# Will this change to a Trainium2 kernel pass its check?

The kernel runs 3 model parts in a row (gemma, jetmoe, whisper) on the 8 cores of one Trainium2 chip. It is written with Tile and Bass and kept as a source tree under src/, which a build step joins into one file. The check builds it, runs it in the instruction-level simulator with the race detector on, and compares the outputs with a reference. The source before the change passes.

## The change

~~~diff
--- a/src/common/plan.py
+++ b/src/common/plan.py
@@ -17,8 +17,7 @@
 JETMOE = {
     "ring": (0, 90112),
     "hs_all": (90112, 11264),
-    "s_ahead": (106496, 512),
-    "mine2": (105472, 1024),
+    "mine1": (105472, 1024),
     "mine0": (159744, 1536),
     "xT": (110592, 16384),
     "recv": (126976, 8192),
@@ -50,9 +49,9 @@
     "w_gate_piped": (0, 2, 4), "w_up_piped": (1, 3, 5),
     "y2": (6, 5), "row_z": (0, 0, 0, 1), "sum_z": (7, 2, 7, 0),
 }
-DOWN_BANKS = ((0, 3), (3, 3), (6, 3), (9, 3), (12, 2), (14, 2))
+DOWN_BANKS = ((0, 3), (3, 3), (6, 3), (9, 1), (10, 3), (13, 3))
 CUT_BANKS = ({"vector": 0, "scalar": 1}, {"vector": 2, "scalar": 3}, {"vector": 4, "scalar": 5})
-AHEAD_BANKS = (((6, 0, 6, None),), ((7, 0, 2, None), (6, 2, 2, 0)), ((7, 0, 6, 1),))
+AHEAD_BANKS = ((6, "vector"), (7, "scalar"))
 WHISPER_BANKS = {
     "columns": 0, "qkv_rows": 1, "qkv_gb": (5, 7), "x_own": 6,
     "qk": 6, "v": 7, "qk_turned": 5, "qkc_turned": 7,
@@ -67,9 +66,9 @@
 KV_BANKS_BESIDE_SCORES = [6, 7]
 check_apart([JETMOE[r] for r in ("ws", "early", "late")], [GEMMA[r] for r in ("hid0", "h2", "wo")])
 check_apart([WHISPER["x"], *WHISPER_LOADED], DENSE.values())
-check_apart([JETMOE[r] for r in ("mine0", "mine2")], [*DENSE.values(), *(WHISPER[r] for r in WHISPER)])
-check_apart([JETMOE[r] for r in ("x", "ws", "rows", "keep", "s_ahead", "recv", "early", "hs_all")], DENSE.values())
+check_apart([JETMOE[r] for r in ("mine0", "mine1")], [*DENSE.values(), *(WHISPER[r] for r in WHISPER)])
+check_apart([JETMOE[r] for r in ("x", "ws", "rows", "keep", "recv", "early", "hs_all")], DENSE.values())
 check_apart([JETMOE["x"]], [WHISPER[r] for r in WHISPER])
-check_apart([JETMOE[r] for r in ("x", "ws", "rows", "keep", "s_ahead", "recv", "early")], WHISPER_EARLY.values())
+check_apart([JETMOE[r] for r in ("x", "ws", "rows", "keep", "recv", "early")], WHISPER_EARLY.values())
 assert GEMMA_Y == JETMOE["x"]
 
--- a/src/jetmoe/ahead.py
+++ b/src/jetmoe/ahead.py
@@ -1,7 +1,7 @@
-from src.common.base import ALU, I32, N_CORES, P, ts
+from src.common.base import ALU, BF16, I32, N_CORES, P, ts
 from src.common.evacuate import copy
-from src.common.matmul import accumulate
-from src.jetmoe.config import DSL, E, FIRST, NEXT_D, PARTS, REST, UA
+from src.common.matmul import accumulate, turn
+from src.jetmoe.config import AHEAD, DSL, E, FIRST, GROUPS, NEXT_D, REST, UA
 def make_spread(k):
     pool, at = k.nc.gpsimd, k.space.used["early"]
     index = k.tile("early", "row_index", [E + 1, P], I32)
@@ -33,6 +33,14 @@
         k.nc.vector.scalar_tensor_tensor(
             k.weigh_ahead[:, u, :], ps[:, 0, :], 16.0 * u, k.gate_of[:], ALU.is_equal, ALU.mult
         )
+def turn_rest(k, bank):
+    first, n = GROUPS[-1]
+    def products():
+        ps = k.bank(bank(), [AHEAD, n, P], BF16)
+        blocks = [k.ahead_cut[:, first + a, :] for a in range(n)]
+        k.last = turn(k.nc, [ps[:, a, :] for a in range(n)], blocks, k.const.ident)
+        return lambda: copy(k.nc, "scalar", k.ahead_send[1][:].rearrange("p (n c) -> p n c", c=P), ps[:])
+    return products
 def send_ahead(k, i):
     return k.ex.scatter(
         k.ahead_recv[i][:], k.ahead_send[i][:], "R (u r) (S f) -> S (R r) u f", sizes=dict(u=UA), announce=False
--- a/src/jetmoe/config.py
+++ b/src/jetmoe/config.py
@@ -29,20 +29,18 @@
 RING = 11
 UP_START = 10
 BLOCKS_BEFORE = 11
-GROUPS = ((0, 6), (6, 6), (12, 4))
+GROUPS = ((0, 6), (6, 4), (10, 6))
 N_GROUPS = len(GROUPS)
-PARTS = ((0, 6, 0), (6, 4, 1), (10, 6, 2))
 DOWN = (
-    [(r, 2, 0, 16) for r in range(0, 16, 2)]
-    + [(16, 3, 0, 6), (19, 3, 0, 6)]
-    + [(16, 3, 6, 6), (19, 3, 6, 6)]
-    + [(16, 3, 12, 4), (19, 2, 12, 4), (21, 1, 12, 4)]
+    [(r, 2, 0, 16) for r in range(0, 12, 2)]
+    + [(r, min(3, NF - r), 0, 10) for r in range(12, NF, 3)]
+    + [(12, 5, 10, 6), (17, 5, 10, 6)]
 )
 SPENT_FROM = len(DOWN) - RING
 RING_PARTS = (0, 2, 6, RING, 2 * N_PIECES + len(DOWN))
 BESIDE = dict(dmas=4, flight=6)
-COMPLETE = (9, 11, 14)
-SEND_BEHIND = COMPLETE[1]
+COMPLETE = (9, 9, 11)
+CUT_TIME = (8, 10)
 FSJ = FSL // 16
 DSL = D // N_CORES
 def group_columns(g):
--- a/src/jetmoe/down.py
+++ b/src/jetmoe/down.py
@@ -4,7 +4,7 @@
 from src.common.matmul import multiply_used, turn
 from src.common.plan import AHEAD_BANKS, CUT_BANKS, DOWN_BANKS
 from src.jetmoe.config import (
-    AHEAD, COMPLETE, DOWN, GROUPS, N_GROUPS, N_PIECES, NEXT_D, NF, PARTS, PER_BANK, SEND_BEHIND, SPENT_FROM, WIN,
+    AHEAD, COMPLETE, CUT_TIME, DOWN, GROUPS, N_GROUPS, N_PIECES, NF, PER_BANK, SPENT_FROM, WIN,
 )
 from src.jetmoe.plan import bank_view, block_place
 def down_place(blk):
@@ -20,19 +20,22 @@
     groups = [GROUPS[g] for g in range(N_GROUPS) if COMPLETE[g] == n]
     spans = [range(first - col, first - col + count) for first, count in groups] or [range(cols)]
     return [(a, c) for span in spans for a in range(rows) for c in span]
-def down_pieces(k, p, pieces):
+def down_pieces(k, p, pieces, between=()):
+    between, count = dict(between), 0
     seen = 0
     for n in pieces:
         row, _, col, cols = DOWN[n]
         piece = k.ring.take(k.nc.tensor, 2 * N_PIECES + n)
         order = down_order(n)
-        ends = {sum(GROUPS[g]) - 1: p.full[g] for g in range(N_GROUPS) if COMPLETE[g] == n}
+        ends = {sum(GROUPS[g]) - 1: p.full[g] for g in range(N_GROUPS - 1) if COMPLETE[g] == n}
         for a, c in order:
             fb, blk = row + a, col + c
             need = max(down_place(blk)[0], fb // PER_BANK) + 1
             if n <= COMPLETE[0] and need > seen:
                 k.nc.tensor.wait_ge(p.upped, need)
                 seen = need
+            between.pop(count, lambda: None)()
+            count += 1
             mm = down_matmul(k, piece[:, ts(a * cols + c, P)], fb, blk)
             sems = [ends[blk]] if fb == NF - 1 and blk in ends else []
             done = [p.spent] if n >= SPENT_FROM else [p.spent, k.ring.freed]
@@ -40,26 +43,22 @@
 def cut_ahead(k, p, g, name):
     nc, b = k.nc, CUT_BANKS[g][name]
     at, n = DOWN_BANKS[b]
-    getattr(nc, name).wait_ge(p.full[g], 1)
-    copy(nc, name, k.ahead_cut[:, at : at + n, :], bank_view(k.ps[b], n, width=AHEAD)).then_inc(p.ahead_cut, 1)
-def turn_ahead(k, p, i):
-    nc, (first, n, g) = k.nc, PARTS[i]
-    nc.tensor.wait_ge(p.ahead_cut, sum(len(CUT_BANKS[h]) for h in range(g + 1)))
-    for b, at, count, before in AHEAD_BANKS[i]:
-        if before is not None:
-            nc.tensor.wait_ge(p.ahead, ahead_banks(before))
-        rows = k.ps[b][0:AHEAD, :].bitcast(BF16)
-        blocks = [k.ahead_cut[:, first + at + a, :] for a in range(count)]
-        turn(nc, [rows[:, ts(a, P)] for a in range(count)], blocks, k.const.ident, raises=(p, [p.ahead_turned]))
-def ahead_banks(i):
-    return sum(len(banks) for banks in AHEAD_BANKS[: i + 1])
-def copy_ahead(k, p, i, n, name):
-    nc, (first, _, _) = k.nc, PARTS[i]
-    b, at, count, _ = AHEAD_BANKS[i][n]
-    getattr(nc, name).wait_ge(p.ahead_turned, ahead_banks(i - 1) + n + 1)
-    column = (first + at) * P
-    dst = k.ahead_send[0][:, column : column + count * P] if column < NEXT_D else k.ahead_send[1][:]
-    copy(nc, name, dst, k.ps[b][0:AHEAD, :].bitcast(BF16)[:, 0 : count * P]).then_inc(p.ahead, 1)
+    getattr(nc, name).wait_ge(*((p.spent, len(DOWN)) if g == N_GROUPS - 1 else (p.full[g], 1)))
+    last = copy(nc, name, k.ahead_cut[:, at : at + n, :], bank_view(k.ps[b], n, width=AHEAD))
+    if g < len(AHEAD_BANKS):
+        last.then_inc(p.ahead_cut[g], 1)
+def turn_ahead(k, p, g):
+    nc, (first, n) = k.nc, GROUPS[g]
+    nc.tensor.wait_ge(p.ahead_cut[g], len(CUT_BANKS[g]))
+    rows = k.ps[AHEAD_BANKS[g][0]][0:AHEAD, :].bitcast(BF16)
+    blocks = [k.ahead_cut[:, first + a, :] for a in range(n)]
+    turn(nc, [rows[:, ts(a, P)] for a in range(n)], blocks, k.const.ident, raises=(p, [p.ahead_turned]))
+def copy_ahead(k, p, g, name):
+    nc, (first, n), (b, engine) = k.nc, GROUPS[g], AHEAD_BANKS[g]
+    if name == engine:
+        getattr(nc, name).wait_ge(p.ahead_turned, g + 1)
+        dst = k.ahead_send[0][:, first * P : (first + n) * P]
+        copy(nc, name, dst, k.ps[b][0:AHEAD, :].bitcast(BF16)[:, 0 : n * P]).then_inc(p.ahead, 1)
 def cut_windows(k, p, g, name):
     nc, b = k.nc, CUT_BANKS[g][name]
     at, n = DOWN_BANKS[b]
@@ -68,34 +67,25 @@
         dst = k.yw[:, at : at + n, :, c, :]
         last = copy(nc, name, dst, src)
     last.then_inc(p.cut[g], 1)
-def cut_group(k, p, g, name, urgent=(), later=()):
-    cut_ahead(k, p, g, name)
-    for i, n in urgent:
-        copy_ahead(k, p, i, n, name)
-    cut_windows(k, p, g, name)
-    for i, n in later:
-        copy_ahead(k, p, i, n, name)
 def cut_done(k, p):
     done = {(p.cut[g], len(CUT_BANKS[g])): [k.ps[b] for b in CUT_BANKS[g].values()] for g in range(N_GROUPS)}
-    done[p.cut[N_GROUPS - 1], len(CUT_BANKS[N_GROUPS - 1])] += [k.yw, k.hid, k.const.ident]
-    done[p.ahead, ahead_banks(1)] = [k.ahead_send[0], k.ps[6]]
-    done[p.ahead, ahead_banks(2)] = [k.ahead_send[1], k.ahead_cut, k.ps[7]]
+    done[p.cut[N_GROUPS - 1], len(CUT_BANKS[N_GROUPS - 1])] += [k.yw, k.ahead_cut, k.hid, k.const.ident]
+    done[p.ahead, len(AHEAD_BANKS)] = [k.ahead_send[0], *(k.ps[b] for b, _ in AHEAD_BANKS)]
     for n in range(SPENT_FROM, len(DOWN)):
         done[p.spent, n + 1] = k.ring.holding(2 * N_PIECES + n, 2 * N_PIECES + n)
     return done
 def down_section(k, p):
     with k.sections.timed("down", cut_done(k, p)):
-        down_pieces(k, p, range(0, COMPLETE[0] + 2))
-        turn_ahead(k, p, 0)
-        down_pieces(k, p, range(COMPLETE[0] + 2, COMPLETE[1] + 2))
-        turn_ahead(k, p, 1)
-        down_pieces(k, p, range(COMPLETE[1] + 2, len(DOWN)))
-        turn_ahead(k, p, 2)
-        cut_group(k, p, 0, "vector")
-        cut_group(k, p, 1, "vector", urgent=[(1, 0)])
-        cut_group(k, p, 2, "vector")
-        cut_group(k, p, 0, "scalar", later=[(0, 0)])
-        cut_group(k, p, 1, "scalar", urgent=[(1, 1)])
-        cut_group(k, p, 2, "scalar", later=[(2, 0)])
-        k.nc.gpsimd.wait_ge(p.spent, SEND_BEHIND)
+        down_pieces(k, p, range(0, COMPLETE[0] + 1))
+        turns = {at: lambda g=g: turn_ahead(k, p, g) for g, at in enumerate(CUT_TIME)}
+        down_pieces(k, p, range(COMPLETE[0] + 1, len(DOWN)), turns)
+        for name in ("vector", "scalar"):
+            for g in (0, 1):
+                cut_ahead(k, p, g, name)
+            for g in (0, 1):
+                copy_ahead(k, p, g, name)
+            for g in (0, 1):
+                cut_windows(k, p, g, name)
+            cut_ahead(k, p, 2, name)
+            cut_windows(k, p, 2, name)
 
--- a/src/jetmoe/fallback.py
+++ b/src/jetmoe/fallback.py
@@ -5,7 +5,7 @@
 from src.common.constants import select
 from src.common.evacuate import scaled
 from src.common.exchange import gather_over_cores, sum_over_cores
-from src.common.matmul import accumulate, turn
+from src.common.matmul import turn
 from src.common.norms import rsqrt_by_root, square_sum
 from src.common.plan import DENSE
 from src.jetmoe.config import (
@@ -37,6 +37,7 @@
     nc.tensor.matmul(place[:], k.over[:], k.const.ones[0:n, 0:1], start=True, stop=True)
     k.flag = k.tile("keep", "flag", [1, 1], I32)
     nc.vector.tensor_copy(k.flag[:], place[:])
+    k.overflows = nc.values_load(k.flag[:], min_val=0, max_val=(N_CORES + 2) * E)
 class Scratch:
     def __init__(self, k):
         tile = Space(k.program.arena, "dense", DENSE, {}).tile
@@ -81,25 +82,31 @@
     dve.memset(s.eps[:], EPS)
     rsqrt_by_root(nc, s.rstd[:], s.std[:], s.ssq[:], 1.0 / D, s.eps[:])
     dve.tensor_scalar(s.h[:], s.x[:], s.rstd[:], None, ALU.mult)
-    for j in range(ND):
-        turned = s.ps[j % 2][:].bitcast(BF16)[:, 0:P]
-        turn(nc, [turned], [s.h[:].rearrange("p (q j) -> p j q", j=ND)[:, j, :]], k.const.ident)
-        scaled(nc, "vector", s.hT[:, j, :], turned, k.gT[:, j : j + 1])
+    with k.tc.For_i(0, ND, 1) as j:
+        turned, one = s.ps[0][:].bitcast(BF16)[:, 0:P], bass.ds(j, 1)
+        block = s.h[:].rearrange("p (q j) -> p j q", j=ND)[:, one, :].rearrange("p o q -> p (o q)")
+        turn(nc, [turned], [block], k.const.ident)
+        scaled(nc, "vector", s.hT[:, one, :].rearrange("p o t -> p (o t)"), turned, k.gT[:, one])
+def add_product(k, ps, lhsT, rhs):
+    k.nc.tensor.matmul(ps, lhsT, rhs, start=False, stop=True, skip_group_check=True)
+def row_of(ap, n):
+    return ap[:, bass.ds(n, 1), :].rearrange("p o c -> p (o c)")
 def project(k, s):
-    nc, n = k.nc, 2
+    nc, n, weights = k.nc, 2, []
+    places = {(m, i): s.ps[2 + 2 * m + i][:, 0:P] for m in range(2) for i in range(n)}
     with k.tc.For_i(0, NF // n, 1) as f:
         for m, name in enumerate(("w_gate", "w_up")):
             v = k.ins[name][:, :, :].rearrange("o (p j) f -> p (o j) f", p=P)
-            w = s.w[:, ts(m, ND * n * P)].rearrange("p (j f) -> p j f", j=ND)
-            k.stream.aside(nc.gpsimd, [(w, v[:, :, bass.ds(f * (n * P), n * P)])])
-            for i in range(n):
-                ps = s.ps[2 + 2 * m + i][:, 0:P]
-                accumulate(nc, ps, [(w[:, j, ts(i, P)], s.hT[:, j, :]) for j in range(ND)])
-                if m == 0:
-                    nc.scalar.activation(s.act[:, ts(i, P)], ps, ACTF.Silu)
-                else:
-                    hid = s.hid[:, bass.ds(f * n + i, 1), :].rearrange("p f t -> p (f t)")
-                    nc.vector.tensor_tensor(hid, ps, s.act[:, ts(i, P)], ALU.mult)
+            weights.append(s.w[:, ts(m, ND * n * P)].rearrange("p (j f) -> p j f", j=ND))
+            k.stream.aside(nc.gpsimd, [(weights[m], v[:, :, bass.ds(f * (n * P), n * P)])])
+        for ps in places.values():
+            nc.vector.memset(ps, 0.0)
+        with k.tc.For_i(0, ND, 1) as j:
+            for (m, i), ps in places.items():
+                add_product(k, ps, row_of(weights[m], j)[:, ts(i, P)], row_of(s.hT[:], j))
+        for i in range(n):
+            nc.scalar.activation(s.act[:, ts(i, P)], places[0, i], ACTF.Silu)
+            nc.vector.tensor_tensor(row_of(s.hid[:], f * n + i), places[1, i], s.act[:, ts(i, P)], ALU.mult)
 def project_down(k, s, part, tokens):
     nc, n = k.nc, 512
     with k.tc.For_i(0, D // n, 1) as c:
@@ -108,7 +115,9 @@
         w = s.w[:].rearrange("p (f d) -> p f d", f=NF)
         k.stream.aside(nc.gpsimd, [(w, v[:, :, cols])])
         ps = s.ps[6][:]
-        accumulate(nc, ps, [(s.hid[:, f, :], w[:, f, :]) for f in range(NF)])
+        nc.vector.memset(ps, 0.0)
+        with k.tc.For_i(0, NF, 1) as f:
+            add_product(k, ps, row_of(s.hid[:], f), row_of(w, f))
         nc.vector.tensor_scalar(s.rows[:], ps, s.weight[:], None, ALU.mult)
         k.stream.aside(nc.gpsimd, [(part[tokens, cols], s.rows[:])])
 def add_shared(k, s, part, rank, move):
--- a/src/jetmoe/order.py
+++ b/src/jetmoe/order.py
@@ -6,7 +6,8 @@
 from src.common.plan import JETMOE
 from src.common.program import Layer
 from src.jetmoe.ahead import (
-    collect_ahead, fill_table, make_spread, send_ahead, send_shared, sum_ahead, turned_pairs, weigh_ahead,
+    collect_ahead, fill_table, make_spread, send_ahead, send_shared, sum_ahead, turn_rest,
+    turned_pairs, weigh_ahead,
 )
 from src.jetmoe.combine import collect, send_rows, store, sum_rows, turn_rows
 from src.jetmoe.config import BLOCKS_BEFORE, D, E, N_GROUPS, ND, OWN, TB
@@ -113,10 +114,8 @@
     k.tc.mark_branch_hint_location("overflow", "LikelyTaken")
     k.ahead_sent = [send_ahead(k, 0)]
     k.ex.settle()
-    return k.nc.gpsimd.nop()
 def fallback(k):
-    flag = k.nc.values_load(k.flag[:], min_val=0, max_val=(N_CORES + 2) * E)
-    with k.tc.If(flag > 0, preferred_fallthrough_block=True, label="overflow"):
+    with k.tc.If(k.overflows > 0, preferred_fallthrough_block=True, label="overflow"):
         recompute_dense(k)
 def handed(k, m, tokens):
     return turned_pairs(k, m, tokens)
@@ -127,6 +126,7 @@
 def others(k, background, bank):
     steps, rows = {}, {}
     def send_rest():
+        background.settle()
         k.ahead_sent.append(send_ahead(k, 1))
     def send(g):
         background.settle()
@@ -144,6 +144,7 @@
     for g in range(N_GROUPS):
         steps[f"turn{g}"] = lambda g=g: background.play(turn_rows(k, g, bank))
         steps[f"send{g}"], steps[f"add{g}"] = (lambda g=g: send(g)), (lambda g=g: add(g))
+    steps["turn_rest"] = lambda: background.play([turn_rest(k, bank)])
     steps.update(send_rest=send_rest, send_shared=send_shared_rows, add_ahead=add_ahead, done=k.ex.settle)
     return dict(steps, open_root=lambda: open_root(k))
 def collections(k):
--- a/src/jetmoe/plan.py
+++ b/src/jetmoe/plan.py
@@ -6,7 +6,7 @@
     AHEAD, CAP, D, DSL, E, FIRST, FSJ, FSL, group_width, N_BANKS, N_GROUPS, ND, NEXT_D, NF, OWN, PIECE, REST, RING,
     STRIDE, T, TB, UA,
 )
-MINE1 = 16384
+MINE2 = 16384
 AHEAD_AT = 1920
 KEEP_JUNK = 16384
 RECV_AT = 18368
@@ -40,11 +40,12 @@
     k.ahead_out = k.tile("keep", "ahead_out", [P, DSL], at=WEIGH_AT + 2 * UA * P + 2 * DSL)
     lay("hs_all", hs_all=[P, FSJ, T])
     k.yw = k.tile("hs_all", "yw", [P, ND, 2, N_CORES, 16], at=0)
-    lay("s_ahead", s_ahead=[P, DSL])
+    k.s_ahead = k.tile("keep", "s_ahead", [P, DSL], at=WEIGH_AT + 2 * UA * P + 4 * DSL)
+    k.pair = k.tile("keep", "pair", [2 * OWN, OWN], at=WEIGH_AT + 2 * UA * P + 6 * DSL)
     k.y_recv = [k.tile("recv", f"y_recv{g}", [P, 2, group_width(g)]) for g in groups]
     k.mine = [
         k.tile(region, f"mine{g}", [OWN, group_width(g)], at=at)
-        for g, (region, at) in enumerate((("mine0", 0), ("x", MINE1), ("mine2", 0)))
+        for g, (region, at) in enumerate((("mine0", 0), ("mine1", 0), ("x", MINE2)))
     ]
     k.ps = [k.bank(i, [P, 512]) for i in range(N_BANKS)]
     k.pipe = Pipeline(k)
@@ -56,9 +57,9 @@
     def __init__(self, k):
         super().__init__()
         alloc = k.tc.alloc_semaphore
-        for name in ("blocks", "gated", "upped", "filled", "taken", "ahead_cut", "ahead_turned"):
+        for name in ("blocks", "gated", "upped", "filled", "taken", "ahead_turned"):
             setattr(self, name, alloc(name))
-        self.full = [alloc(f"full{g}") for g in range(N_GROUPS)]
+        self.full, self.ahead_cut = ([alloc(f"{n}{g}") for g in range(N_GROUPS - 1)] for n in ("full", "ahead_cut"))
         steps = k.sections.listed("step", 6 + N_GROUPS)
         self.started, self.tile3, self.summed, self.sent, self.spent, self.ahead, *self.cut = steps
 
--- a/src/jetmoe/route.py
+++ b/src/jetmoe/route.py
@@ -7,7 +7,7 @@
     return columns.rearrange("p (b i) -> p i b", b=OTHERS)
 def make_constants(k):
     pool = k.nc.gpsimd
-    k.space.lay(k, "early", lower=[P, P], before=[P, E + 1], pair=[2 * OWN, OWN])
+    k.space.lay(k, "early", lower=[P, P], before=[P, E + 1])
     less_than(pool, k.lower[:], 1)
     less_than(pool, k.before[:, 0:E], ROWS)
     pool.memset(k.before[:, E : E + 1], 1.0)
--- a/src/schedule.py
+++ b/src/schedule.py
@@ -49,8 +49,7 @@
 def jetmoe_to_whisper(j, w):
     whisper.load(w)
     w.others = jetmoe.others(j, w.background, w.next_bank)
-    left = jetmoe.send_first(j)
-    whisper.beside_sends(w, left)
+    jetmoe.send_first(j)
     jetmoe.fallback(j)
     whisper.open_exchange(w)
     whisper.take_input(w, j.ex, partial(jetmoe.handed, j), lambda: jetmoe.announce_ahead(j))
--- a/src/whisper/loads.py
+++ b/src/whisper/loads.py
@@ -35,13 +35,10 @@
     w_cq = whole(k.w_cq, runs(ins["w_cq"], NK))
     k.stream.load("whisper_x", [*first, *w_qkv])
     k.stream.load("whisper_rows", rest)
-    k.k_loads = [mem[0], *halves(k.w_ck, wck)]
-    k.next_loads = [mem[1], mem[2], *w_o, mem[3], w_cq, mem[4], mem[5]]
+    k.k_loads = [mem[0], *halves(k.w_ck, wck), mem[1], *w_o, mem[2], mem[3], w_cq, mem[4], mem[5]]
     k.v_loads = halves(k.w_cv, wcv)
 def load_k(k, after):
-    k.stream.load("whisper_k", k.k_loads, after=after)
-def load_next(k, after):
-    k.stream.load("whisper_next", k.next_loads, after=after, flight=IN_FLIGHT)
+    k.stream.load("whisper_k", k.k_loads, after=after, flight=IN_FLIGHT)
 def load_late(k, after):
     ins = k.ins
     k.space.lay(k, "late", w_up=[P, NK, UP], w_down=(NM, [P, D]))
--- a/src/whisper/order.py
+++ b/src/whisper/order.py
@@ -13,7 +13,7 @@
 from src.whisper.cross_query import (
     cross_q, cross_q_products, cross_q_tiles, cross_qc_tile, fold_cq, spread_cq, swap_cq,
 )
-from src.whisper.loads import load_input, load_k, load_last, load_late, load_next, own_gain
+from src.whisper.loads import load_input, load_k, load_last, load_late, own_gain
 from src.whisper.mlp import exchange_partials, final_residual, fold_up, gather_output, mlp, reduce_columns
 from src.whisper.plan import input_tiles, remote_tiles
 from src.whisper.project import co_projection, input_columns, o_projection, residual
@@ -42,75 +42,70 @@
     constants(k)
     k.remote = remote_tiles(k)
     k.background = Background(k, kv_units(k), conflicts)
-def beside_sends(k, left):
-    for g in range(3):
-        k.others[f"turn{g}"]()
-    k.background.settle()
-    load_k(k, left)
 def open_exchange(k):
     k.ex = Exchange(k.net, [tile[:] for tile in k.remote], sends=19, lanes=1, stream="whisper", tally=True)
 def take_input(k, exchange, summands, announce):
+    warm = partial(keep_warm, k)
     k.nc.scalar.preload_act_table_set("natural_log_exp_and_others")
     x = input_columns(k, exchange, summands, announce)
     run(x, 1)
     k.lnA, out = feature_columns(k, k.rowsA, k.early_tile, "lnA", "columns")
     out()
+    warm(2, 1)
     run(x)
-    k.others["send_shared"]()
-    k.others["send0"]()
     for i in range(3):
         fold_qkv(k, i)
     k.fold_qkv.split()
-    k.background.run("T00 T01 k_bias K00a K01a")
-    spread_qkv(k)
-    k.background.run("K00b K01b")
+    warm(2, 1)
 def self_attention(k):
     run, warm, others = k.background.run, partial(keep_warm, k), k.others
     project_qkv(k, 0)
     project_qkv(k, 1)
-    load_next(k, k.mark["x"])
+    load_k(k, k.mark["x"])
+    spread_qkv(k)
     more_constants(k)
     evacuate_qk(k)
     swap_c(k)
-    others["send1"]()
     project_qkv(k, 2)
-    run("T10")
+    others["turn0"]()
     self_transposes(k)
-    run("T11")
+    others["turn1"]()
     self_scores(k, 0)
     self_scores(k, 1)
     evacuate_v(k)
-    run("T20 K10 K11 T21")
+    others["turn2"]()
+    run("T00 T01 k_bias K00 K01")
     self_softmax(k, 0)
     self_softmax(k, 1)
     self_mix_transpose(k, (0, 1))
-    run("M0")
+    run("T10 T11")
     self_mix(k, (0, 1))
     gather_mixO(k)
-    run("K20")
+    run("T20 K10")
     self_transposes_c(k)
-    run("K21")
+    run("K11 T21")
     self_scores(k, 2)
     self_softmax(k, 2)
-    run("T30 T31")
+    run("M0 K20")
     self_mix_transpose(k, (2,))
-    warm(1, 4)
+    run("K21")
     self_mix(k, (2,))
     gather_mixC(k)
+    others["turn_rest"]()
     others["open_root"]()
-    others["send_rest"]()
-    others["send2"]()
+    others["send_shared"]()
+    others["send0"]()
 def self_output(k):
     run, others = k.background.run, k.others
     row_tables(k)
     late_constants(k)
-    run("own T40 K30 K31 T41 T50 K40 K41 T51")
+    run("own T30 T31 T40 K30 K31 T41")
     k.background.settle()
     k.res1 = residual(k, k.xb, 4, 0, "res1")
-    o_projection(k, lambda: run("M2"), lambda: run("norms"))
-    run("K50 K51 M4 v_bias")
+    o_projection(k, lambda: run("K40"), lambda: run("norms"))
+    others["send1"]()
+    run("T50 K41 M2 T51 v_bias K50 K51 M4")
     fold_cq(k)
-    others["add_ahead"]()
 def value(k, f):
     k.background.run("V%d0 V%d1" % (f, f))
     k.background.settle()
@@ -120,8 +115,9 @@
     bg.settle()
     swap_k(k, 0, 4)
     swap_k(k, 4, 6)
+    others["send_rest"]()
+    others["send2"]()
     others["done"]()
-    drip(k, 1)
     cross_q_products(k)
     load_late(k, k.mark["cq"])
     spread_cq(k)
@@ -136,23 +132,21 @@
     cross_scores(k, 0)
     cross_qc_tile(k)
     cross_softmax(k, 0)
-    others["add1"]()
-    others["add2"]()
     run("V10 V11")
     bg.settle()
     swap_v(k, 0, 2)
-    drip(k, 2)
     cross_scores(k, 1)
     value(k, 2)
-    drip(k, 2)
     cross_softmax(k, 1)
     k.nc.scalar.preload_act_table_set("gelu_apprx_tanh_and_others")
     value(k, 3)
-    drip(k, 2)
+    others["add1"]()
     value(k, 4)
-    drip(k, 1)
+    others["add_ahead"]()
     cross_norm(k, 0)
+    others["add2"]()
     value(k, 5)
+    drip(k, 4)
 def cross_mixing(k):
     for g in range(2):
         for j in range(2):
@@ -165,14 +159,13 @@
     cross_mix(k, [(0, 5), (1, 5)], last=True)
     cross_out(k)
     gather_cmix(k)
-    drip(k, 1)
+    drip(k, 6)
 def cross_output(k, stores):
     warm = partial(keep_warm, k)
     warm(6, 6)
     fold_up(k, (0, 1, 2))
     co_projection(k, lambda: warm(2, 3))
     fold_up(k, (3, 4))
-    drip(k, 1)
     assert not k.drips
     load_last(k, k.mark["x2s"])
     k.background.loads += stores()
~~~

## Review

The diff replaces the region mine2 at offset 105472 by mine1, drops the s_ahead region at 106496, and leaves the other JETMOE regions in src/common/plan.py. Which regions, in bytes, surround 105472 to 106496 in that file, and what do the placement checks there compare?

~~~text
$ cat -n src/common/plan.py | sed -n '1,76p'
1	from src.common.arena import check_apart
2	CONST = (210688, 1568)
3	GEMMA = {
4	    "h2": (0, 18432),
5	    "hid0": (18432, 18432),
6	    "hid1": (36864, 18432),
7	    "hid2": (55296, 18432),
8	    "hid3": (73728, 18432),
9	    "wo": (92160, 9216),
10	    "wr": (101376, 9216),
11	    "w0": (110592, 24576),
12	    "w1": (135168, 24576),
13	    "w2": (159744, 24576),
14	    "keep": (184320, 26368),
15	}
16	GEMMA_Y = (162176, 18432)
17	JETMOE = {
18	    "ring": (0, 90112),
19	    "hs_all": (90112, 11264),
20	    "s_ahead": (106496, 512),
21	    "mine2": (105472, 1024),
22	    "mine0": (159744, 1536),
23	    "xT": (110592, 16384),
24	    "recv": (126976, 8192),
25	    "rows": (135168, 8064),
26	    "ws": (143232, 11264),
27	    "early": (154496, 5248),
28	    "x": (162176, 18432),
29	    "late": (180608, 3712),
30	    "keep": (184320, 23808),
31	}
32	DENSE = {"w": (0, 24576), "hid": (110592, 11264), "x": (65728, 16384)}
33	WHISPER_LOADED = [(32768, 32960), (86208, 3904)]
34	WHISPER = {
35	    "remote": (0, 32768),
36	    "first": (32768, 57344),
37	    "memT": (90112, 15360),
38	    "late": (106496, 28672),
39	    "wide": (143232, 15744),
40	    "work": (180608, 22080),
41	    "x": (208128, 2560),
42	    "gain": (212256, 32),
43	}
44	WHISPER_EARLY = {"early": (110592, 16384)}
45	GEMMA_BANKS = {
46	    "xT": (0, 1, 6), "rot": 7, "k": 2, "v": 3, "q": (4, 5),
47	    "scores": 6, "turned": 1, "mix": 7,
48	    "gain": (2, 3), "y": (2, 3), "row_y": 1, "row_x": 1, "sum_y": 0, "sum_x": 6, "x1T": 0, "r2": 6,
49	    "w_gate": (4, 2), "w_up": (5, 3),
50	    "w_gate_piped": (0, 2, 4), "w_up_piped": (1, 3, 5),
51	    "y2": (6, 5), "row_z": (0, 0, 0, 1), "sum_z": (7, 2, 7, 0),
52	}
53	DOWN_BANKS = ((0, 3), (3, 3), (6, 3), (9, 3), (12, 2), (14, 2))
54	CUT_BANKS = ({"vector": 0, "scalar": 1}, {"vector": 2, "scalar": 3}, {"vector": 4, "scalar": 5})
55	AHEAD_BANKS = (((6, 0, 6, None),), ((7, 0, 2, None), (6, 2, 2, 0)), ((7, 0, 6, 1),))
56	WHISPER_BANKS = {
57	    "columns": 0, "qkv_rows": 1, "qkv_gb": (5, 7), "x_own": 6,
58	    "qk": 6, "v": 7, "qk_turned": 5, "qkc_turned": 7,
59	    "self_scores": (6, 5, 7), "self_P": 6, "self_mix": 5,
60	    "project": (5, 6), "gram": 7,
61	    "memT": (0, 1),
62	    "cq_rows": 0, "cq_gb": 5, "cq": 7, "cq_turned": 7, "cqc": 5,
63	    "scores": (0, 3), "P": (0, 1, 3, 4), "norm": 0, "mix": 2, "mix_c": 5,
64	    "up_gb": 4, "x2_turned": 7, "up": (0, 1, 2, 3, 4), "ln3": 6, "down": (7, 5, 0), "reduce": 4,
65	}
66	KV_BANKS = [2, 3, 4]
67	KV_BANKS_BESIDE_SCORES = [6, 7]
68	check_apart([JETMOE[r] for r in ("ws", "early", "late")], [GEMMA[r] for r in ("hid0", "h2", "wo")])
69	check_apart([WHISPER["x"], *WHISPER_LOADED], DENSE.values())
70	check_apart([JETMOE[r] for r in ("mine0", "mine2")], [*DENSE.values(), *(WHISPER[r] for r in WHISPER)])
71	check_apart([JETMOE[r] for r in ("x", "ws", "rows", "keep", "s_ahead", "recv", "early", "hs_all")], DENSE.values())
72	check_apart([JETMOE["x"]], [WHISPER[r] for r in WHISPER])
73	check_apart([JETMOE[r] for r in ("x", "ws", "rows", "keep", "s_ahead", "recv", "early")], WHISPER_EARLY.values())
74	assert GEMMA_Y == JETMOE["x"]
~~~

Region memT ends at 90112+15360=105472 and late starts at 106496, so mine1 has 1024 bytes that no WHISPER region shares; keep (from 184320) overlaps work, which ends at 180608+22080=202688. In src/jetmoe/plan.py, named by the diff, who else lies in keep, where the change places s_ahead and pair?

~~~text
$ cat -n src/jetmoe/plan.py | sed -n '1,80p'
1	from functools import partial
2	from src.common.base import F32, N_CORES, P
3	from src.common.sections import Signals
4	from src.common.stream import Ring
5	from src.jetmoe.config import (
6	    AHEAD, CAP, D, DSL, E, FIRST, FSJ, FSL, group_width, N_BANKS, N_GROUPS, ND, NEXT_D, NF, OWN, PIECE, REST, RING,
7	    STRIDE, T, TB, UA,
8	)
9	MINE1 = 16384
10	AHEAD_AT = 1920
11	KEEP_JUNK = 16384
12	RECV_AT = 18368
13	WEIGH_AT = 20832
14	def place_tiles(k):
15	    lay, groups = partial(k.space.lay, k), range(N_GROUPS)
16	    lay("xT", xT=[P, ND, T])
17	    lay("ws", ws=[P, 2, ND, FSL])
18	    k.free("xT", "ws")
19	    lay("x", F32, sg=[P, NF, CAP])
20	    k.free("x")
21	    lay("x", y=[P, TB, D])
22	    lay("xT", hid=[P, NF, CAP])
23	    k.y_send = [k.tile("ws", f"y_send{g}", [P, 2, group_width(g)]) for g in groups]
24	    lay("rows", hT=[P, ND, CAP], hsT=[P, 2, T], hs_last=[P, FSL])
25	    lay("keep", wsd=[P, FSJ, DSL])
26	    lay("keep", F32, sg_s=[P, FSL], sg_last=[P, FSL])
27	    lay("keep", hs=(2, [P, FSL]), s_send=[P, TB, DSL], sx=[P, D])
28	    k.junk = k.tile("keep", "junk", [P, D], at=KEEP_JUNK)
29	    lay("early", gates=[P, TB, E])
30	    k.ring = Ring(k.tc, [k.tile("ring", f"ring{i}", [P, PIECE]) for i in range(RING)])
31	    at = AHEAD_AT
32	    k.ahead_cut = k.tile("rows", "ahead_cut", [P, ND, AHEAD], at=at)
33	    at += 2 * ND * AHEAD
34	    k.ahead_send = [k.tile("rows", "ahead0", [AHEAD, NEXT_D], at=at)]
35	    k.ahead_send += [k.tile("rows", "ahead1", [AHEAD, D - NEXT_D], at=at + 2 * NEXT_D)]
36	    k.ahead_recv = [k.tile("keep", "ahead_recv0", [P, UA, FIRST], at=RECV_AT)]
37	    k.ahead_recv += [k.tile("keep", "ahead_recv1", [P, UA, REST], at=RECV_AT + 2 * UA * FIRST)]
38	    k.weigh_ahead = k.tile("keep", "weigh_ahead", [P, UA, P], at=WEIGH_AT)
39	    k.x_ahead = k.tile("keep", "x_ahead", [P, DSL], at=WEIGH_AT + 2 * UA * P)
40	    k.ahead_out = k.tile("keep", "ahead_out", [P, DSL], at=WEIGH_AT + 2 * UA * P + 2 * DSL)
41	    lay("hs_all", hs_all=[P, FSJ, T])
42	    k.yw = k.tile("hs_all", "yw", [P, ND, 2, N_CORES, 16], at=0)
43	    lay("s_ahead", s_ahead=[P, DSL])
44	    k.y_recv = [k.tile("recv", f"y_recv{g}", [P, 2, group_width(g)]) for g in groups]
45	    k.mine = [
46	        k.tile(region, f"mine{g}", [OWN, group_width(g)], at=at)
47	        for g, (region, at) in enumerate((("mine0", 0), ("x", MINE1), ("mine2", 0)))
48	    ]
49	    k.ps = [k.bank(i, [P, 512]) for i in range(N_BANKS)]
50	    k.pipe = Pipeline(k)
51	def block_place(bank, slot):
52	    return bank[:, slot * STRIDE : slot * STRIDE + CAP]
53	def bank_view(bank, n, at=0, width=CAP):
54	    return bank[:, 0 : n * STRIDE].rearrange("p (a s) -> p a s", s=STRIDE)[:, :, at : at + width]
55	class Pipeline(Signals):
56	    def __init__(self, k):
57	        super().__init__()
58	        alloc = k.tc.alloc_semaphore
59	        for name in ("blocks", "gated", "upped", "filled", "taken", "ahead_cut", "ahead_turned"):
60	            setattr(self, name, alloc(name))
61	        self.full = [alloc(f"full{g}") for g in range(N_GROUPS)]
62	        steps = k.sections.listed("step", 6 + N_GROUPS)
63	        self.started, self.tile3, self.summed, self.sent, self.spent, self.ahead, *self.cut = steps
~~~

Tiles weigh_ahead, x_ahead and ahead_out lie in keep from WEIGH_AT 20832, and the change sets s_ahead and pair behind them; those lines do not show every resident of keep. Which lines in src/jetmoe place tiles in keep, or touch s_ahead, pair, mine, y_recv, ahead_recv or ahead_sent?

~~~text
$ grep -rnE '"keep"|s_ahead|\bpair\b|k\.mine\b|y_recv|ahead_recv|ahead_sent|x_ahead|ahead_out' src/jetmoe
src/jetmoe/dispatch.py:12:        k.mean_square, k.rstd = (k.tile("keep", n, [P, TB], F32) for n in ("mean_square", "rstd"))
src/jetmoe/dispatch.py:38:    hi = k.tile("keep", "rs_hi", [P, TB])
src/jetmoe/dispatch.py:39:    lo = k.tile("keep", "rs_lo", [P, TB])
src/jetmoe/dispatch.py:47:    k.slot_rstd = k.tile("keep", "slot_rstd", [P, CAP], F32)
src/jetmoe/owners.py:26:    k.starts = k.tile("keep", "starts", [1, E + 1], I32)
src/jetmoe/owners.py:42:    k.mask_own = k.tile("keep", "mask_own", [OWN, E])
src/jetmoe/owners.py:45:    k.own_pos = k.tile("keep", "own_pos", [OWN, 2, E], F32)
src/jetmoe/owners.py:50:    ext = k.tile("keep", "ext", [OWN, E], F32)
src/jetmoe/owners.py:52:    loc = k.tile("keep", "loc", [OWN, E], F32)
src/jetmoe/owners.py:54:    r1 = k.tile("keep", "r1", [OWN, E], F32)
src/jetmoe/owners.py:56:    weight = k.tile("keep", "weight", [OWN, E], F32)
src/jetmoe/owners.py:58:    k.q = k.tile("keep", "q", [OWN, 2, E, 16])
src/jetmoe/owners.py:66:    k.weigh = k.tile("keep", "weigh", [P, 2, OWN])
src/jetmoe/fallback.py:16:    k.groups = k.tile("keep", "groups", [P, 2, n])
src/jetmoe/fallback.py:23:    k.limit = k.tile("keep", "limit", [n, 1], F32)
src/jetmoe/fallback.py:29:    over = k.tile("keep", "over", [n, E + 1], F32)
src/jetmoe/fallback.py:32:    k.over = k.tile("keep", "over16", [n, 1])
src/jetmoe/fallback.py:38:    k.flag = k.tile("keep", "flag", [1, 1], I32)
src/jetmoe/fallback.py:65:    move([(own[:, :], k.sx[OWN : 2 * OWN, :]), (ahead[:, :], k.x_ahead[:])])
src/jetmoe/fallback.py:125:    dve.tensor_tensor(columns, columns, k.x_ahead[:], ALU.add)
src/jetmoe/fallback.py:148:    dve.tensor_copy(k.x_ahead[:], columns)
src/jetmoe/fallback.py:153:    for nothing in (k.s_ahead, k.s_send, k.weigh, k.weigh_ahead):
src/jetmoe/route.py:10:    k.space.lay(k, "early", lower=[P, P], before=[P, E + 1], pair=[2 * OWN, OWN])
src/jetmoe/route.py:14:    pool.memset(k.pair[:], 0.0)
src/jetmoe/route.py:16:        select(pool, by_tile(k.pair[:]), ALU.not_equal, 1.0, -half, 1, (-OTHERS, -1))
src/jetmoe/order.py:81:    remote = [k.hs_all, k.s_ahead, *k.ahead_recv, *k.y_recv]
src/jetmoe/order.py:83:    k.ex = Exchange(k.net, remote, sends=2 + 2 + len(k.ahead_recv) + N_GROUPS + len(more), lanes=4)
src/jetmoe/order.py:114:    k.ahead_sent = [send_ahead(k, 0)]
src/jetmoe/order.py:124:    k.ex.announce(k.ahead_sent[0])
src/jetmoe/order.py:130:        k.ahead_sent.append(send_ahead(k, 1))
src/jetmoe/order.py:142:        k.ex.announce(k.ahead_sent[1])
src/jetmoe/plan.py:25:    lay("keep", wsd=[P, FSJ, DSL])
src/jetmoe/plan.py:26:    lay("keep", F32, sg_s=[P, FSL], sg_last=[P, FSL])
src/jetmoe/plan.py:27:    lay("keep", hs=(2, [P, FSL]), s_send=[P, TB, DSL], sx=[P, D])
src/jetmoe/plan.py:28:    k.junk = k.tile("keep", "junk", [P, D], at=KEEP_JUNK)
src/jetmoe/plan.py:36:    k.ahead_recv = [k.tile("keep", "ahead_recv0", [P, UA, FIRST], at=RECV_AT)]
src/jetmoe/plan.py:37:    k.ahead_recv += [k.tile("keep", "ahead_recv1", [P, UA, REST], at=RECV_AT + 2 * UA * FIRST)]
src/jetmoe/plan.py:38:    k.weigh_ahead = k.tile("keep", "weigh_ahead", [P, UA, P], at=WEIGH_AT)
src/jetmoe/plan.py:39:    k.x_ahead = k.tile("keep", "x_ahead", [P, DSL], at=WEIGH_AT + 2 * UA * P)
src/jetmoe/plan.py:40:    k.ahead_out = k.tile("keep", "ahead_out", [P, DSL], at=WEIGH_AT + 2 * UA * P + 2 * DSL)
(61 lines in all)
~~~

The listing shows many small keep tiles without an offset, and s_ahead among the Exchange remotes at src/jetmoe/order.py line 81, the file holding send_rest of the diff. In what order does that file send, announce and collect?

~~~text
$ cat -n src/jetmoe/order.py | sed -n '72,151p'
72	    sum_squares(k, 1)
73	    norm_scales(k, 0)
74	    gather_tile(k, 3)
75	    for b in (2, 3):
76	        sum_squares(k, b)
77	    for h in range(2):
78	        transpose_half(k, 3, h, "vector")
79	    norm_scales(k, 1)
80	def connect(k, more):
81	    remote = [k.hs_all, k.s_ahead, *k.ahead_recv, *k.y_recv]
82	    remote = [k.sx[0:OWN, :], *(tile[:] for tile in remote), *more]
83	    k.ex = Exchange(k.net, remote, sends=2 + 2 + len(k.ahead_recv) + N_GROUPS + len(more), lanes=4)
84	def before_routed(k):
85	    shared_products(k, 0)
86	    hs = [shared_activate(k, 0)]
87	    shared_products(k, 1)
88	    slot_scales_prepare(k)
89	    slot_scales(k)
90	    hs.append(shared_activate(k, 1))
91	    evacuate_gathered(k, (ND - 1,))
92	    shared_products(k, 2)
93	    shared_turn(k, 0, hs[0])
94	    evacuate_gathered(k, range(0, 4))
95	    shared_turn(k, 1, hs[1])
96	    hs.append(shared_activate(k, 2))
97	    evacuate_gathered(k, range(4, BLOCKS_BEFORE))
98	    shared_products(k, 3)
99	    shared_turn(k, 2, hs[2])
100	def routed(k):
101	    p = k.pipe
102	    keep_own_rows(k)
103	    gate_section(k, p)
104	    sent = shared_gather_send(k)
105	    load_window_starts(k)
106	    up_start_section(k, p)
107	    for arrival in sent:
108	        k.ex.announce(arrival)
109	    up_section(k, p)
110	    k.ex.announce(send_shared(k))
111	    down_section(k, p)
112	def send_first(k):
113	    k.tc.mark_branch_hint_location("overflow", "LikelyTaken")
114	    k.ahead_sent = [send_ahead(k, 0)]
115	    k.ex.settle()
116	    return k.nc.gpsimd.nop()
117	def fallback(k):
118	    flag = k.nc.values_load(k.flag[:], min_val=0, max_val=(N_CORES + 2) * E)
119	    with k.tc.If(flag > 0, preferred_fallthrough_block=True, label="overflow"):
120	        recompute_dense(k)
121	def handed(k, m, tokens):
122	    return turned_pairs(k, m, tokens)
123	def announce_ahead(k):
124	    k.ex.announce(k.ahead_sent[0])
125	def open_root(k):
126	    k.ex_root = Exchange(k.net, [k.y[:]], sends=N_GROUPS * (TB - 1) + 1, lanes=1, stream="root")
127	def others(k, background, bank):
128	    steps, rows = {}, {}
129	    def send_rest():
130	        k.ahead_sent.append(send_ahead(k, 1))
131	    def send(g):
132	        background.settle()
133	        rows[g] = send_rows(k, g)
134	    def send_shared_rows():
135	        rows["shared"] = shared_rows_exchange(k)
136	    def add(g):
137	        if g == 0:
138	            k.ex.announce(rows["shared"])
139	        k.ex.announce(rows[g])
140	        background.play(sum_rows(k, g, bank))
141	    def add_ahead():
142	        k.ex.announce(k.ahead_sent[1])
143	        background.play(sum_ahead(k, bank))
144	    for g in range(N_GROUPS):
145	        steps[f"turn{g}"] = lambda g=g: background.play(turn_rows(k, g, bank))
146	        steps[f"send{g}"], steps[f"add{g}"] = (lambda g=g: send(g)), (lambda g=g: add(g))
147	    steps.update(send_rest=send_rest, send_shared=send_shared_rows, add_ahead=add_ahead, done=k.ex.settle)
148	    return dict(steps, open_root=lambda: open_root(k))
149	def collections(k):
150	    parts = [lambda g=g, b=b: collect(k, g, b) for g in range(N_GROUPS) for b in range(1, TB)]
151	    return [lambda: collect_ahead(k), *parts]
~~~

src/jetmoe/ahead.py is in the diff, where turn_rest fills ahead_send[1]. How do send_ahead, sum_ahead and collect_ahead read s_ahead, ahead_recv and the banks?

~~~text
$ cat -n src/jetmoe/ahead.py | sed -n '1,75p'
1	from src.common.base import ALU, I32, N_CORES, P, ts
2	from src.common.evacuate import copy
3	from src.common.matmul import accumulate
4	from src.jetmoe.config import DSL, E, FIRST, NEXT_D, PARTS, REST, UA
5	def make_spread(k):
6	    pool, at = k.nc.gpsimd, k.space.used["early"]
7	    index = k.tile("early", "row_index", [E + 1, P], I32)
8	    k.gate_of = k.tile("early", "gate_of", [P, P], at=at)
9	    pool.iota(index[:].rearrange("p (e r) -> p e r", e=E), pattern=[[0, E], [1, P // E]], base=0, channel_multiplier=0)
10	    k.spread = k.tile("early", "spread", [E + 1, P])
11	    pool.tensor_scalar(k.spread[:], index[:], -1.0, None, ALU.mult)
12	    block = k.spread[0:E, :]
13	    pool.memset(block, 1.0)
14	    pool.affine_select(
15	        out=block, in_=block, pattern=[[1, P]], compare_op=ALU.is_ge, fill=0.0, base=0, channel_multiplier=-(P // E)
16	    )
17	    pool.affine_select(
18	        out=block, in_=block, pattern=[[-1, P]], compare_op=ALU.is_ge, fill=0.0, base=P // E - 1,
19	        channel_multiplier=P // E,
20	    )
21	def fill_table(k):
22	    k.table = k.tile("late", "table", [E + 1, 2, P])
23	    for n, (name, last) in enumerate((("slots", 1.0), ("gates", 0.0))):
24	        k.nc.vector.memset(k.table[:, n, :], last)
25	        k.nc.vector.tensor_copy(k.table[0:E, n, :], k.routing[name])
26	def weigh_ahead(k):
27	    ps = k.bank(4, [P, 2, P])
28	    k.nc.tensor.matmul(
29	        ps[:].rearrange("p a t -> p (a t)"), k.spread[:], k.table[:].rearrange("p a t -> p (a t)"), start=True, stop=True
30	    )
31	    copy(k.nc, "vector", k.gate_of[:], ps[:, 1, :])
32	    for u in range(UA):
33	        k.nc.vector.scalar_tensor_tensor(
34	            k.weigh_ahead[:, u, :], ps[:, 0, :], 16.0 * u, k.gate_of[:], ALU.is_equal, ALU.mult
35	        )
36	def send_ahead(k, i):
37	    return k.ex.scatter(
38	        k.ahead_recv[i][:], k.ahead_send[i][:], "R (u r) (S f) -> S (R r) u f", sizes=dict(u=UA), announce=False
39	    )
40	def split_columns(rank):
41	    lo, hi, parts = rank * DSL, (rank + 1) * DSL, []
42	    for owner in range(N_CORES):
43	        for first, n, at in ((owner * FIRST, FIRST, 0), (NEXT_D + owner * REST, REST, FIRST)):
44	            a, b = max(lo, first), min(hi, first + n)
45	            if a < b:
46	                parts.append((owner, slice(a - first + at, b - first + at), slice(a - lo, b - lo)))
47	    return parts
48	SPLIT_ENGINES = {
49	    (0, 0): 4, (0, 1): 4, (1, 1): 2, (1, 2): 4, (1, 3): 2, (2, 3): 4, (2, 4): 4, (3, 4): 2, (3, 5): 4, (3, 6): 2,
50	    (4, 6): 4, (4, 7): 4, (5, 0): 4, (5, 1): 2, (5, 2): 2, (6, 2): 2, (6, 3): 2, (6, 4): 2, (6, 5): 2, (7, 5): 2,
51	    (7, 6): 2, (7, 7): 4,
52	}
53	def send_shared(k):
54	    def moves(rank):
55	        return [(to, [(k.s_ahead[:, there], k.s_send[:, 0, here])]) for to, there, here in split_columns(rank)]
56	    return k.ex.route(moves, SPLIT_ENGINES, [k.s_ahead[:]])
57	def turned_pairs(k, m, tokens):
58	    ident = k.const.ident[0:tokens, 0:tokens]
59	    here = [(of[0:tokens, m:FIRST:2], ident) for of in (k.x_ahead, k.s_ahead)]
60	    return here, [(k.ahead_recv[0][:, u, m::2], k.weigh_ahead[:, u, 0:tokens]) for u in range(UA)]
61	def sum_ahead(k, bank):
62	    def unit(i):
63	        def products():
64	            at, n = (0, FIRST) if i == 0 else (FIRST, REST)
65	            ps = k.bank(bank(), [P, n])
66	            pairs = [(k.const.ident[:], of[:, at : at + n]) for of in (k.x_ahead, k.s_ahead)]
67	            pairs += [(k.weigh_ahead[:, u, :], k.ahead_recv[i][:, u, :]) for u in range(UA)]
68	            k.last = accumulate(k.nc, ps[:], pairs)
69	            return lambda: copy(k.nc, "scalar", k.ahead_out[:, at : at + n], ps[:])
70	        return products
71	    return [unit(i) for i in range(2)]
72	def collect_ahead(k):
73	    def pieces(rank):
74	        return [
75	            (k.y[:, 0, ts(rank, FIRST)], k.ahead_out[:, 0:FIRST]),
~~~

The old s_ahead in late was summed by add_ahead before load_late; the new order sums later, from keep, and pair joins keep. The hazards are room in keep, y_recv or mine under late loads, the replacement of full2 by p.spent, cyclic waits at the turns, and a late ahead_send[1]. How do Space.tile and lay assign offsets?

~~~text
$ grep -rnE 'class Space|def tile\(|def lay\(|def free\(|used\[|def check_apart|^KEEP|^AHEAD|^UA|^FIRST|^REST|^NEXT_D|^OWN|^CAP|^STRIDE|^P =|^E,|^E =|^SEND|^PER_BANK|^WIN|^T\b|^TB|^D\b|^DSL' src
src/jetmoe/config.py:2:T = 512
src/jetmoe/config.py:3:TB = T // P
src/jetmoe/config.py:4:D = 2048
src/jetmoe/config.py:5:NEXT_D = 1280
src/jetmoe/config.py:7:E = 8
src/jetmoe/config.py:14:FIRST, REST = NEXT_D // N_CORES, (D - NEXT_D) // N_CORES
src/jetmoe/config.py:15:AHEAD = 64
src/jetmoe/config.py:16:UA = AHEAD // 16
src/jetmoe/config.py:19:OWN = OTHERS * ROWS
src/jetmoe/config.py:20:CAP = 168
src/jetmoe/config.py:21:WIN = 32
src/jetmoe/config.py:22:STRIDE = 170
src/jetmoe/config.py:23:PER_BANK = 3
src/jetmoe/config.py:45:SEND_BEHIND = COMPLETE[1]
src/jetmoe/config.py:47:DSL = D // N_CORES
src/jetmoe/plan.py:10:AHEAD_AT = 1920
src/jetmoe/plan.py:11:KEEP_JUNK = 16384
src/jetmoe/ahead.py:6:    pool, at = k.nc.gpsimd, k.space.used["early"]
src/whisper/config.py:2:T = 96
src/whisper/config.py:3:D = 1280
src/gemma/config.py:2:T = 512
src/gemma/config.py:4:D = 2304
src/gemma/config.py:13:CAP = 50.0
src/common/base.py:8:P = 128
src/common/arena.py:9:def check_apart(one, other):
src/common/arena.py:24:class Space:
src/common/arena.py:32:    def tile(self, region, name, shape, dtype=BF16, at=None):
src/common/arena.py:36:            at = self.used[region]
src/common/arena.py:37:            self.used[region] += need
src/common/arena.py:40:    def lay(self, owner, region, dtype=BF16, **shapes):
src/common/arena.py:47:    def free(self, *regions):
src/common/arena.py:49:            self.used[region] = 0
src/common/plan.py:55:AHEAD_BANKS = (((6, 0, 6, None),), ((7, 0, 2, None), (6, 2, 2, 0)), ((7, 0, 6, 1),))
~~~

The diff of src/jetmoe/ahead.py shows turn_rest taking the last group, by the diff of src/jetmoe/config.py six blocks from block 10, through a background bank. The diff puts add_ahead behind load_late and moves add1 and add2, which stood behind it already, further back. Where in src are load_late, load_k and mark, and do those lines show the releases?

~~~text
$ grep -rnE 'load_late|load_last|load_k|\.mark\b|def drip|def settle|def play|def announce|def holding|def timed|def listed|\bp\.spent|ahead_turned|ahead_cut|p\.full' src
src/jetmoe/down.py:29:        ends = {sum(GROUPS[g]) - 1: p.full[g] for g in range(N_GROUPS) if COMPLETE[g] == n}
src/jetmoe/down.py:38:            done = [p.spent] if n >= SPENT_FROM else [p.spent, k.ring.freed]
src/jetmoe/down.py:43:    getattr(nc, name).wait_ge(p.full[g], 1)
src/jetmoe/down.py:44:    copy(nc, name, k.ahead_cut[:, at : at + n, :], bank_view(k.ps[b], n, width=AHEAD)).then_inc(p.ahead_cut, 1)
src/jetmoe/down.py:47:    nc.tensor.wait_ge(p.ahead_cut, sum(len(CUT_BANKS[h]) for h in range(g + 1)))
src/jetmoe/down.py:52:        blocks = [k.ahead_cut[:, first + at + a, :] for a in range(count)]
src/jetmoe/down.py:53:        turn(nc, [rows[:, ts(a, P)] for a in range(count)], blocks, k.const.ident, raises=(p, [p.ahead_turned]))
src/jetmoe/down.py:59:    getattr(nc, name).wait_ge(p.ahead_turned, ahead_banks(i - 1) + n + 1)
src/jetmoe/down.py:82:    done[p.ahead, ahead_banks(2)] = [k.ahead_send[1], k.ahead_cut, k.ps[7]]
src/jetmoe/down.py:84:        done[p.spent, n + 1] = k.ring.holding(2 * N_PIECES + n, 2 * N_PIECES + n)
src/jetmoe/down.py:100:        k.nc.gpsimd.wait_ge(p.spent, SEND_BEHIND)
src/jetmoe/order.py:123:def announce_ahead(k):
src/jetmoe/plan.py:32:    k.ahead_cut = k.tile("rows", "ahead_cut", [P, ND, AHEAD], at=at)
src/jetmoe/plan.py:59:        for name in ("blocks", "gated", "upped", "filled", "taken", "ahead_cut", "ahead_turned"):
src/whisper/mlp.py:96:            summed.append(s.mark(last, 0, [k.hid, k.w_down[-1], *dn] if b == 2 else ()))
src/whisper/mlp.py:100:            s.mark(copy(nc, engine, k.y3[:, lo:hi, :], dn[b][:]), n, [k.y3, dn[b]])
src/whisper/mlp.py:114:    unordered(k.tc, own, k.mark["cleared"], "ordered through rstd")
src/whisper/order.py:16:from src.whisper.loads import load_input, load_k, load_last, load_late, load_next, own_gain
src/whisper/order.py:31:        self.mark = {}
src/whisper/order.py:34:def drip(k, n=1):
src/whisper/order.py:49:    load_k(k, left)
src/whisper/order.py:71:    load_next(k, k.mark["x"])
src/whisper/order.py:126:    load_late(k, k.mark["cq"])
src/whisper/order.py:177:    load_last(k, k.mark["x2s"])
src/whisper/order.py:179:    k.background.load_rest(k.mark["x2s"])
src/whisper/project.py:58:    k.mark.setdefault("o", last)
src/whisper/project.py:71:    k.mark[name + "s"] = k.ex.last_send
src/whisper/vectors.py:30:    k.mark["cleared"] = k.nc.gpsimd.memset(k.OUT[:], 0.0)
src/whisper/self_attn.py:20:    k.mark.setdefault("x", last)
src/whisper/cross_query.py:15:    k.mark["cq"] = accumulate(k.nc, k.cq_ps[:], [(k.X1[:, a, :], k.w_cq[:, a, :]) for a in range(NK)])
src/whisper/loads.py:41:def load_k(k, after):
src/whisper/loads.py:45:def load_late(k, after):
src/whisper/loads.py:58:def load_last(k, after):
src/gemma/mlp.py:36:            multiplied.append(s.mark(last, pe, read if multiplied else ()))
src/gemma/mlp.py:39:        s.wait(nc.scalar, s.mark(scaled_gate, dve, [ps["w_gate"]]))
src/gemma/mlp.py:41:        activated = s.mark(activation, act, [gate])
src/gemma/mlp.py:44:        s.wait(nc.vector, activated, s.mark(scaled_up, dve, [ps["w_up"], k.r2]))
src/gemma/mlp.py:46:        s.mark(hidden, dve, [gelu, up, h])
src/common/sections.py:4:    def listed(self, kind, n):
src/common/sections.py:11:    def timed(self, name, done):
(48 lines in all)
~~~

The last two greps did not show the releases; they put Space.tile at src/common/arena.py line 32, advancing used at lines 36 to 37, and load_late at src/whisper/loads.py line 45. Region recv begins at 126976, inside late. Which late tiles overlie y_recv, and what orders their loads after the adds?

~~~text
$ cat -n src/whisper/loads.py | sed -n '10,68p'
10	    qkv = [k.b_qkv], [(k.b_qkv[:, ts(n, CW)], row(k.ins["b_" + s][:])) for n, s in enumerate("qkv")]
11	    first = [rows(k.rowsA, "g_a b_a"), qkv]
12	    rest = [rows(k.b_ck, "b_ck"), rows(k.rowsB, "g_c b_c g_m b_m"), rows(k.rowsO, "b_o b_co b_down")]
13	    return first, [*rest, rows(k.b_cv, "b_cv"), rows(k.b_cq, "b_cq"), rows(k.b_up, "b_up")]
14	def own_gain(k):
15	    k.own_g = k.tile("gain", "own_g", [CW // 2, 2])
16	    mine = k.ins["g_a"][bass.ds(k.program.rank("scalar") * CW, CW)]
17	    k.stream.aside(k.nc.scalar, [(k.own_g[:], mine.rearrange("(q m) -> q m", m=2))])
18	def load_input(k):
19	    ins = k.ins
20	    heads, own = (2, [P, 5, 320]), [P, NK, CW]
21	    first, rest = vectors(k)
22	    k.space.lay(k, "first", w_qkv=(3, own), w_ck=heads, mem=(NF, [P, D]), w_oO=[P, NC, CW], w_oC=[P, 2, CW])
23	    k.space.lay(k, "first", w_cq=own, w_cv=heads)
24	    k.space.lay(k, "wide", w_coO=[P, NC, CW], w_coC=[64, 4, CW])
25	    memr = tiles_of(ins["mem"])
26	    wck, wcv = runs(ins["w_ck"], NK), runs(ins["w_cv"], NK)
27	    wo = ins["w_o"][:, :].rearrange("(i r) c -> r i c", r=320)
28	    mem = [whole(k.mem[f], memr[:, f]) for f in range(NF)]
29	    def halves(tiles, src):
30	        return [whole(t, src[:, 5 * n : 5 * n + 5]) for n, t in enumerate(tiles)]
31	    w_qkv = [whole(w, runs(ins["w_" + s], NK)) for w, s in zip(k.w_qkv, "qkv")]
32	    mid = ins["w_o"][:, :].rearrange("(i r) c -> i r c", r=320)[:, 128:192].rearrange("i (s q) c -> i s (q c)", q=2)
33	    w_o = [([k.w_oO], [(k.w_oO[:, 0::2], wo[0:128]), (k.w_oO[:, 1::2], wo[192:320])])]
34	    w_o += [([k.w_oC], [(k.w_oC[:].rearrange("p q c -> p (q c)"), mid)])]
35	    w_cq = whole(k.w_cq, runs(ins["w_cq"], NK))
36	    k.stream.load("whisper_x", [*first, *w_qkv])
37	    k.stream.load("whisper_rows", rest)
38	    k.k_loads = [mem[0], *halves(k.w_ck, wck)]
39	    k.next_loads = [mem[1], mem[2], *w_o, mem[3], w_cq, mem[4], mem[5]]
40	    k.v_loads = halves(k.w_cv, wcv)
41	def load_k(k, after):
42	    k.stream.load("whisper_k", k.k_loads, after=after)
43	def load_next(k, after):
44	    k.stream.load("whisper_next", k.next_loads, after=after, flight=IN_FLIGHT)
45	def load_late(k, after):
46	    ins = k.ins
47	    k.space.lay(k, "late", w_up=[P, NK, UP], w_down=(NM, [P, D]))
48	    wco = ins["w_co"][:, :].rearrange("(i r) c -> r i c", r=320)
49	    wup = runs(ins["w_up"], NK)
50	    wdown = ins["w_down"][:, :].rearrange("(p m) c -> p m c", m=NM)
51	    wd = [whole(w, wdown[:, m]) for m, w in enumerate(k.w_down)]
52	    k.last_loads = wd[LAST:]
53	    loads = [
54	        *k.v_loads, ([k.w_coO], [(k.w_coO[:, 0::2], wco[0:128]), (k.w_coO[:, 1::2], wco[192:320])]), whole(k.w_coC, wco[128:192]),
55	        in_steps(k.w_up, wup, 2), *wd[:LAST],
56	    ]
57	    k.stream.load("whisper_late", loads, after=after, flight=LATE_IN_FLIGHT)
58	def load_last(k, after):
59	    k.stream.load("whisper_last", k.last_loads, after=after)
~~~

Lines 47 to 57 lay w_up and w_down in late and defer w_down from LAST on to load_last; add1 and add2 stood behind load_late before the change already. How large is LAST, and where are the units K00 (formerly K00a and K00b) built?

~~~text
$ grep -rnE '^(LAST|NM|UP|NK)\b|LAST, |def kv_units|def conflicts|K[%{]|K0|class Background|values_load|class Exchange|lanes\b|k\.pair|[^_]make_constants\(|place_tiles\(|"add0"|routing_limit|\.overflows|def check_over|def turn_rows|over16' src
src/jetmoe/owners.py:20:    k.pairs = k.tile("early", "mine_total", [P, 2])
src/jetmoe/owners.py:21:    pool.tensor_copy(k.pairs[:], sums[:, 0:2])
src/jetmoe/owners.py:30:    _, k.start_of = k.nc.values_load_multi_w_load_instructions(
src/jetmoe/owners.py:35:    _, (k.n_slots,) = k.nc.values_load_multi_w_load_instructions(
src/jetmoe/fallback.py:32:    k.over = k.tile("keep", "over16", [n, 1])
src/jetmoe/route.py:8:def make_constants(k):
src/jetmoe/route.py:14:    pool.memset(k.pair[:], 0.0)
src/jetmoe/route.py:16:        select(pool, by_tile(k.pair[:]), ALU.not_equal, 1.0, -half, 1, (-OTHERS, -1))
src/jetmoe/route.py:43:        starts=[(k.pairs[:, 0:1], k.before[:]), (k.pairs[:, 1:2], ones[:, 0 : E + 1])],
src/jetmoe/order.py:31:    place_tiles(k)
src/jetmoe/order.py:34:    make_constants(k)
src/jetmoe/order.py:83:    k.ex = Exchange(k.net, remote, sends=2 + 2 + len(k.ahead_recv) + N_GROUPS + len(more), lanes=4)
src/jetmoe/order.py:118:    flag = k.nc.values_load(k.flag[:], min_val=0, max_val=(N_CORES + 2) * E)
src/jetmoe/order.py:126:    k.ex_root = Exchange(k.net, [k.y[:]], sends=N_GROUPS * (TB - 1) + 1, lanes=1, stream="root")
src/jetmoe/plan.py:14:def place_tiles(k):
src/jetmoe/combine.py:5:def turn_rows(k, g, bank):
src/jetmoe/combine.py:25:            sx = k.sx[0 : k.pair.shape[0], :][:, first * P + cols.start : first * P + cols.stop]
src/jetmoe/combine.py:26:            ps = k.bank(bank(), [k.pair.shape[1], cols.stop - cols.start])
src/jetmoe/combine.py:27:            pairs = [(k.pair[:], sx)] + [(k.weigh[:, u, :], k.y_recv[g][:, u, cols]) for u in range(2)]
src/whisper/cross_kv.py:8:def conflicts(pending, name):
src/whisper/cross_kv.py:10:def kv_units(k):
src/whisper/cross_kv.py:81:                units[f"K{f}{n}{part}"] = unit
src/whisper/config.py:4:NK = 10
src/whisper/config.py:9:UP = 640
src/whisper/config.py:10:NM = 5
src/whisper/config.py:16:LAST = 3
src/whisper/order.py:51:    k.ex = Exchange(k.net, [tile[:] for tile in k.remote], sends=19, lanes=1, stream="whisper", tally=True)
src/whisper/order.py:64:    k.background.run("T00 T01 k_bias K00a K01a")
src/whisper/order.py:66:    k.background.run("K00b K01b")
src/whisper/order.py:131:    others["add0"]()
src/whisper/loads.py:4:from src.whisper.config import CW, D, IN_FLIGHT, LAST, LATE_IN_FLIGHT, NC, NF, NK, NM, UP
src/gemma/order.py:26:    place_tiles(k)
src/gemma/order.py:28:    k.ex = Exchange(k.net, [tile[:] for tile in early], sends=24, lanes=6, stream="early")
src/gemma/order.py:117:    k.ex_hid = Exchange(k.net, [tile[:] for tile in (*k.hid.values(), k.rows["z"])], sends=16, lanes=7, stream="hid")
src/gemma/order.py:147:    k.ex_out = Exchange(k.net, [tile[:] for tile in (*k.y_all, k.zg_all)], sends=5, lanes=5, stream="out")
src/gemma/plan.py:5:def place_tiles(k):
src/common/steps.py:17:class Background:
src/common/exchange.py:14:class Exchange:
src/common/exchange.py:15:    def __init__(self, net, buffers, sends, lanes, stream=None, tally=False):
src/common/exchange.py:17:        self.block = net.block(buffers, sends + lanes, stream)
(44 lines in all)
~~~

LAST is 3: w_down[0..2] start at 106496+10*640*2=119296 and end at 119296+3*1280*2=126976, where recv begins, so load_late stays off y_recv. Line 81 of src/whisper/cross_kv.py names units K{f}{n}{part}. Does that file, unchanged, still make K00, and from which mem and w_ck halves?

~~~text
$ cat -n src/whisper/cross_kv.py | sed -n '8,87p'
8	def conflicts(pending, name):
9	    return pending[0] == "T" and name[0] != "T" and pending[1] == name[1]
10	def kv_units(k):
11	    nc = k.nc
12	    k.space.lay(k, "memT", memT=[P, NK, HF])
13	    k.space.lay(k, "remote", kn=[P, 2 * HF], kco=[P, HF], vn=[P, NF, 320])
14	    k.space.lay(k, "remote", F32, b_ckf=[P, 3])
15	    k.kv_banks = list(KV_BANKS)
16	    def bank():
17	        k.kv_banks.append(k.kv_banks.pop(0))
18	        return k.kv_banks[-1]
19	    k.next_bank = bank
20	    def frames(f):
21	        return slice(128 * f, 128 * f + 128)
22	    def transpose(f, half):
23	        def unit():
24	            pt = k.bank("memT", [P, 5, 128], BF16, turn=half)
25	            blocks = [k.mem[f][:, 5 * half + a :: NK] for a in range(5)]
26	            k.last = turn(nc, [pt[:, a, :] for a in range(5)], blocks, k.const.ident)
27	            dst = k.memT[:, 5 * half : 5 * half + 5, frames(f)]
28	            return lambda: copy(nc, "scalar" if half or f in ON_ACT else "vector", dst, pt[:])
29	        return unit
30	    def k_heads(f, n):
31	        cell = {}
32	        dst, bias = k.kn[:, HF * n + 128 * f : HF * n + 128 * f + 128], k.b_ckf[:, n : n + 1]
33	        cols = slice(192 * n, 192 * n + 128)
34	        def multiply(half):
35	            pairs = [(k.w_ck[half][:, a, cols], k.memT[:, 5 * half + a, frames(f)]) for a in range(5)]
36	            k.last = accumulate(nc, cell["ps"][:], pairs, start=half == 0, stop=half == 1)
37	        def first():
38	            cell["ps"] = k.bank(bank(), [P, 128])
39	            multiply(0)
40	        def second():
41	            multiply(1)
42	            return lambda: shifted(nc, "scalar" if n or f in ON_ACT else "vector", dst, cell["ps"][:], bias)
43	        def whole():
44	            first()
45	            return second()
46	        return first, second, whole
47	    def k_middle(f):
48	        def unit():
49	            ps = k.bank(bank(), [P, 128])
50	            for a in range(NK):
51	                for b in range(2):
52	                    nc.tensor.matmul(
53	                        ps[ts(b, 64), :], lhsT=k.w_ck[a // 5][:, a % 5, 128:192], rhs=k.memT[:, a, frames(f + b)],
54	                        start=a == 0, stop=a == NK - 1,
55	                    )
56	            def out():
57	                for b in range(2):
58	                    shifted(nc, "scalar", k.kco[0:64, frames(f + b)], ps[ts(b, 64), :], k.b_ckf[ts(b, 64), 2:3])
59	            return out
60	        return unit
61	    def v_frames(f):
62	        cell = {}
63	        def multiply(half):
64	            pairs = [(k.memT[:, 5 * half + a, frames(f)], k.w_cv[half][:, a, :]) for a in range(5)]
65	            k.last = accumulate(nc, cell["ps"][:], pairs, start=half == 0, stop=half == 1)
66	        def first():
67	            cell["ps"] = k.bank(bank(), [P, 320])
68	            multiply(0)
69	        def second():
70	            ps = cell["ps"]
71	            multiply(1)
72	            return lambda: nc.vector.tensor_tensor(out=k.vn[:, f, :], in0=ps[:], in1=k.b_cvb[:], op=ALU.add)
73	        return [first, second]
74	    k_bias, norms, own, v_bias = vector_units(k, bank)
75	    units = dict(k_bias=k_bias, norms=norms, own=own, v_bias=v_bias)
76	    for f in range(NF):
77	        v = v_frames(f)
78	        for n in range(2):
79	            units[f"T{f}{n}"] = transpose(f, n)
80	            for part, unit in zip(("a", "b", ""), k_heads(f, n)):
81	                units[f"K{f}{n}{part}"] = unit
82	            units[f"V{f}{n}"] = v[n]
83	        if f % 2 == 0:
84	            units[f"M{f}"] = k_middle(f)
85	    return units
86	def swap_k(k, lo, hi):
87	    at = slice(128 * lo, 128 * hi)
~~~

The part "" at lines 80 to 81 keeps K00, and turn2 still precedes T00, so memT follows the reads of yw. The delayed sends read s_send and y_send, and the delayed adds sx and weigh, in keep and ws, which work and wide overlap. Which whisper tiles lie in work and wide?

~~~text
$ grep -rnE '"work"|"wide"|space\.free|k\.free\(|early_tile|work_tile|def (lay|free|tile)\b' src/whisper
src/whisper/cross_attn.py:11:        k.c_mx, k.c_nm = (k.tile("work", n, [120, 2], F32) for n in ("c_mx", "c_nm"))
src/whisper/cross_attn.py:12:        k.c_sum = k.tile("work", "c_sum", [120, 3], F32)
src/whisper/cross_attn.py:13:        k.PT = k.tile("wide", "PT", [P, 12, 240])
src/whisper/cross_attn.py:26:    k.P.append(k.tile("wide", f"P{j}", [120, 2 * HF]))
src/whisper/cross_attn.py:49:        k.c_rl = k.tile("work", "c_rl", [120, 2], F32)
src/whisper/cross_attn.py:50:        k.c_R = k.tile("work", "c_R", [120, 2, T])
src/whisper/cross_attn.py:51:        k.c_RC = k.tile("work", "c_RC", [120, TC])
src/whisper/cross_attn.py:64:    k.norm = k.tile("work", "norm", [P, T + TC], F32)
src/whisper/cross_attn.py:84:    k.cmixO = k.tile("work", "cmixO", [P, T])
src/whisper/cross_attn.py:85:    k.cmixC = k.tile("work", "cmixC", [64, TC])
src/whisper/mlp.py:15:        k.upGB = k.tile("work", "upGB", [P, NM, 2], F32)
src/whisper/mlp.py:21:    k.res3 = k.tile("work", "res3", [T, CW], F32)
src/whisper/mlp.py:27:    bc = k.tile("work", "ln3_bc", [P, 2, T], F32)
src/whisper/mlp.py:28:    dg = k.tile("work", "ln3_dg", [T, 2, 2, T])
src/whisper/mlp.py:29:    k.hid = k.tile("work", "hid", [P, NM, T])
src/whisper/mlp.py:30:    pre = k.tile("work", "pre", [P, NM, T], F32)
src/whisper/mlp.py:54:    st = k.tile("work", "ln3_tot", [T, 4], F32)
src/whisper/mlp.py:58:    rstd = k.tile("work", "ln3_rstd", [T, 1], F32)[:]
src/whisper/mlp.py:79:    k.y3 = k.tile("work", "y3", [P, NK, T])
src/whisper/mlp.py:109:    k.yc = k.tile("work", "yc", [T, CW])
src/whisper/order.py:29:        self.early_tile = partial(Space(program.arena, "whisper", WHISPER_EARLY, {}).tile, "early")
src/whisper/order.py:30:        self.work_tile = partial(self.tile, "work")
src/whisper/order.py:56:    k.lnA, out = feature_columns(k, k.rowsA, k.early_tile, "lnA", "columns")
src/whisper/project.py:17:    half, raw = (k.early_tile(f"x0{n}", [CW // 2, 2, T]) for n in "hr")
src/whisper/project.py:21:    k.xb = k.early_tile("xb", [CW // 2, 2, T], F32)
src/whisper/project.py:23:    st, k.junk = k.early_tile("x0_st", [T, 2], F32), k.tile("work", "junk", [T, T], F32)
src/whisper/project.py:28:    scaled_res = k.tile("work", name + "_g", [80, 2, T], F32)
src/whisper/project.py:34:        final = k.tile("work", name + "_f", [80, 2, T], F32)
src/whisper/project.py:52:    half = k.tile("work", name + "h", [80, 2, T])
src/whisper/project.py:65:    raw = k.tile("work", name + "r", [80, 2, T])
src/whisper/project.py:69:    st = k.tile("work", name + "_st", [T, 2], F32)
src/whisper/project.py:72:    full = k.tile("work", name + "f", [80, 2, T], F32)
src/whisper/vectors.py:64:        k.lnB, out = feature_columns(k, k.rowsB, k.work_tile, "lnB", bank())
src/whisper/vectors.py:73:        k.own = k.tile("work", "own", [80, 2, 7], F32)
src/whisper/vectors.py:78:        k.b_cvb = k.tile("work", "b_cv_bc", [P, 320])
src/whisper/self_attn.py:10:        k.fold_qkv = Fold(k, "qkv", k.early_tile, k.w_qkv, k.b_qkv)
src/whisper/self_attn.py:23:    k.qk = k.tile("work", "qk", [T, 2, CW])
src/whisper/self_attn.py:26:    k.v = k.early_tile("v", [T, CW])
src/whisper/self_attn.py:34:    k.qkT = k.early_tile("qkT", [P, 2, T])
src/whisper/self_attn.py:38:    k.qkcT = k.tile("work", "qkcT", [64, 2, T])
(48 lines in all)
~~~

Work holds at most 22080 bytes in all. Left open: pair now starts at 184320+23392=207712, in the keep of GEMMA as well, and make_constants clears it on gpsimd. Which GEMMA tiles lie in keep?

~~~text
$ grep -rnE '"keep"|keep=|KEEP|\bat=|space\.free|k\.free|"late"|jetmoe\.(load|constants|begin|start|prepare|[a-z_]+\()' src/gemma
src/gemma/norm.py:6:    gain = k.tile("keep", name, shape, F32)
src/gemma/order.py:102:    k.free("hid0", "hid1", "hid2", "hid3")
src/gemma/order.py:116:    k.rows["z"] = k.tile("keep", "rows_z", [P, P], F32, at=XS_AT)
src/gemma/order.py:119:    k.free("wo")
src/gemma/order.py:127:    k.free("w0")
src/gemma/order.py:137:            k.free("w1")
src/gemma/order.py:141:    k.free("w2", "wr")
src/gemma/order.py:144:    k.y_all = [k.tile("w2", f"y{t}", [P, N_CORES, COLS], at=GEMMA_Y[0] - GEMMA["w2"][0] + t * 2 * D) for t in range(NT)]
src/gemma/plan.py:19:    lay("keep", ga_raw=[P, KD], xs=[P, NT, COLS], gm_raw=[P, 2], gr_raw=[16, 2], junk=[P, COLS], x1=[P, NT, COLS])
src/gemma/plan.py:20:    lay("keep", F32, sx=[P, NT], sx_eps=[P, NT], ra=[P, NT], r2=[P, NT, P], diag=[P, P], gate=[P, 3, P])
src/gemma/plan.py:21:    lay("keep", F32, st=(2, [P, 8]), shares=(NT, [P, 8]), r=(NT, [P, 8]))
src/gemma/plan.py:22:    lay("keep", x1T=(NT, [P, 2, P]), x1rT=(NT, [16, 2, P]), gelu=(2, [P, 3, P]), up=(2, [P, 3, P]))
src/gemma/plan.py:23:    lay("keep", hid_mine=(5, [P, 3, P]))
src/gemma/plan.py:24:    k.row = {n: k.tile("keep", f"row_{n}", [P, P], F32) for n in "yx"}
src/gemma/plan.py:25:    k.rows = {n: k.tile("keep", f"rows_{n}", [P, P], F32) for n in "yx"}
src/gemma/attention.py:8:    pool, k.mask = k.nc.gpsimd, k.tile("keep", "mask", [P, 3, P])
src/gemma/loads.py:39:    k.free(f"w{g}")
~~~

The grep shows keep tiles of GEMMA laid by src/gemma/plan.py lines 19 to 25, and mask, but not which line uses the tile at pair's bytes last, so that hazard stays open. The lines on late, wide, the turns and the units close most others. Does the changed kernel pass the check?

## Verdict

1. The change regroups the down blocks, turns the last six after the section, and moves sends and adds later. add_ahead preceded load_late, which guarded s_ahead at 106496 inside late; now it follows.
2. This weighs most: s_ahead moves to keep at 184320+22880=207200, ending at 207712. work ends at 202688 and whisper x starts at 208128, so no load reaches it. x_ahead, weigh_ahead and ahead_recv also lie at or above 202688.
3. w_down[0..2] end at 126976, where recv starts; LAST=3 defers the rest to load_last, after the adds.
4. mine1 fills 105472 to 106496, between memT and late. turn2 reads yw before T00 writes memT. rows, 135168 to 143232, lies between late and wide.
5. In the down section, turns wait for both cuts of a group, the cuts wait for full[g], and copies come after both cuts: no cycle. Group 2 waits for p.spent at len(DOWN), likely raised once per piece.
6. K00 exists through part "".
7. send2 and settle stand before load_late, so w_coO likely follows the y_send reads. sx likely lies above the work tiles used by then.
8. Open: pair over GEMMA's keep (last use unread), the lanes of Exchange (send order is unchanged; announcing now follows it), the early values_load and the fallback loops. Each is likely harmless.

Forecast: passes.

## The check

~~~text
tile_stack_gemma_jetmoe_whisper.py: 52 modules, 3338 lines
Relative error of output 0 in the simulator: 7.891e-03
Relative error of output 1 in the simulator: 8.938e-03
Relative error of output 2 in the simulator: 9.926e-03
1 passed
~~~

## What the pass rests on

The changed kernel passed. The lines read so far single out the placing of s_ahead in keep, since add_ahead now follows load_late. How does src/common/arena.py, which defines Space.tile, hand out bytes, and would two tiles over the same bytes be refused or left to overlap?

~~~text
$ cat -n src/common/arena.py | sed -n '1,60p'
1	from src.common.base import BF16, BYTES, F32, product
2	SBUF_BYTES = 212992
3	N_BANKS = 8
4	BANK_BYTES = 2048
5	def rounded(n, to=32):
6	    return (n + to - 1) // to * to
7	def overlap(a, b):
8	    return a[0] < b[0] + b[1] and b[0] < a[0] + a[1]
9	def check_apart(one, other):
10	    shared = [(a, b) for a in one for b in other if overlap(a, b)]
11	    assert not shared, shared
12	class Arena:
13	    def __init__(self, sbuf, psum):
14	        self.sbuf, self.psum, self.count = sbuf, psum, 0
15	    def place(self, name, shape, dtype, at):
16	        size = product(shape[1:]) * BYTES[dtype]
17	        assert 0 <= at and at + size <= SBUF_BYTES and at % 32 == 0, (name, at, size)
18	        return self.sbuf.tile(list(shape), dtype, name=name, offset=at)
19	    def bank(self, name, shape, dtype, bank):
20	        size = product(shape[1:]) * BYTES[dtype]
21	        assert bank * BANK_BYTES + size <= N_BANKS * BANK_BYTES, (name, bank, size)
22	        self.count += 1
23	        return self.psum.tile(list(shape), dtype, name=f"{name}_{self.count}", offset=bank * BANK_BYTES)
24	class Space:
25	    def __init__(self, arena, layer, regions, banks):
26	        self.arena, self.layer, self.regions, self.banks = arena, layer, regions, banks
27	        ranges = sorted(regions.values())
28	        for n, one in enumerate(ranges):
29	            check_apart([one], ranges[n + 1 :])
30	        assert sum(ranges[-1]) <= SBUF_BYTES, (layer, ranges[-1])
31	        self.used = dict.fromkeys(regions, 0)
32	    def tile(self, region, name, shape, dtype=BF16, at=None):
33	        first, size = self.regions[region]
34	        need = rounded(product(shape[1:]) * BYTES[dtype])
35	        if at is None:
36	            at = self.used[region]
37	            self.used[region] += need
38	        assert at + need <= size, (self.layer, region, name, at, need, size)
39	        return self.arena.place(f"{self.layer}_{name}", shape, dtype, first + at)
40	    def lay(self, owner, region, dtype=BF16, **shapes):
41	        for name, shape in shapes.items():
42	            if isinstance(shape, tuple):
43	                tiles = [self.tile(region, f"{name}{i}", shape[1], dtype) for i in range(shape[0])]
44	            else:
45	                tiles = self.tile(region, name, shape, dtype)
46	            setattr(owner, name, tiles)
47	    def free(self, *regions):
48	        for region in regions:
49	            self.used[region] = 0
50	    def bank(self, role, shape, dtype=F32, turn=0):
51	        banks = role if isinstance(role, int) else self.banks[role]
52	        if not isinstance(banks, int):
53	            banks = banks[turn % len(banks)]
54	        return self.arena.bank(f"{self.layer}_{role}", shape, dtype, banks)
~~~

Space.tile only checks its own region, so one layer's tile may lie over another's, and line 18 passes a fixed offset to the pool. What does lib/concourse say of a fixed-offset tile that overlaps a live one?

~~~text
$ grep -rnE 'offset[^s].*(overlap|releas|alias)|(overlap|releas).*offset|implicit.*releas|release.*overlap|waiting for tile slot|last (use|access)|potentially conflicting' lib/concourse
(library or docs, not printed)
~~~

Putting s_ahead back at its old place would set it inside late, where w_up begins. Which lines of src now name s_ahead or mine1?

~~~text
$ grep -rnE 's_ahead|mine1|"add_ahead"|load_late\(|k\.pair =' src
src/jetmoe/fallback.py:162:    for nothing in (k.s_ahead, k.s_send, k.weigh, k.weigh_ahead):
src/jetmoe/order.py:82:    remote = [k.hs_all, k.s_ahead, *k.ahead_recv, *k.y_recv]
src/jetmoe/plan.py:43:    k.s_ahead = k.tile("keep", "s_ahead", [P, DSL], at=WEIGH_AT + 2 * UA * P + 4 * DSL)
src/jetmoe/plan.py:44:    k.pair = k.tile("keep", "pair", [2 * OWN, OWN], at=WEIGH_AT + 2 * UA * P + 6 * DSL)
src/jetmoe/plan.py:48:        for g, (region, at) in enumerate((("mine0", 0), ("mine1", 0), ("x", MINE2)))
src/jetmoe/ahead.py:63:        return [(to, [(k.s_ahead[:, there], k.s_send[:, 0, here])]) for to, there, here in split_columns(rank)]
src/jetmoe/ahead.py:64:    return k.ex.route(moves, SPLIT_ENGINES, [k.s_ahead[:]])
src/jetmoe/ahead.py:67:    here = [(of[0:tokens, m:FIRST:2], ident) for of in (k.x_ahead, k.s_ahead)]
src/jetmoe/ahead.py:74:            pairs = [(k.const.ident[:], of[:, at : at + n]) for of in (k.x_ahead, k.s_ahead)]
src/whisper/order.py:122:    load_late(k, k.mark["cq"])
src/whisper/order.py:145:    others["add_ahead"]()
src/whisper/loads.py:42:def load_late(k, after):
src/common/plan.py:20:    "mine1": (105472, 1024),
src/common/plan.py:69:check_apart([JETMOE[r] for r in ("mine0", "mine1")], [*DENSE.values(), *(WHISPER[r] for r in WHISPER)])
~~~

The src lines show s_ahead placed at src/jetmoe/plan.py line 43 and read by sum_ahead in src/jetmoe/ahead.py; lib/concourse gave just an unrelated stub, lib/concourse/ap.pyi line 22. What do the docs say of tiles whose fixed offsets overlap while the older one is still read?

~~~text
$ grep -rnE 'overlap|same bytes|older tile|earlier tile|releas(e|ed|es)' docs
(library or docs, not printed)
~~~

The grep pointed to docs/trainium-docs/programming-models/02-tile.md, line 48 on hand-placed tiles, with waits added at a first write, and line 62 on a build deadlock. What happens when the newer tile is first written while later instructions in program order still read the older one?

~~~text
$ cat -n docs/trainium-docs/programming-models/02-tile.md | sed -n '44,92p'
(library or docs, not printed)
~~~

Line 48 of that page says that tiles placed by offset may overlap, and that Tile holds the first write to one until the older tiles, written before it on those bytes, have been used for the last time; lines 62 and 63 name cases in which the compile deadlocks instead. Moving s_ahead back would thus hold up w_up until add_ahead has read s_ahead, or deadlock the compile. The third group has no full semaphore, so its cuts rest on the count of p.spent. Does lowering that count by one make the kernel fail?

In src/jetmoe/down.py, cut_ahead for the last group waits until p.spent reaches len(DOWN), 12. This holds the copies from banks 4 and 5 until the last piece, (17, 5, 10, 6), has finished adding to blocks 10 to 15. At 11 the cuts may start after the piece (12, 5, 10, 6). The turns order just the first matmuls of that piece, and nothing read orders the last piece before the copies. Vector and scalar should read the banks while the tensor engine still accumulates there, which the race detector should report as a RaceCondition.

~~~diff
--- a/src/jetmoe/down.py
+++ b/src/jetmoe/down.py
@@ -43,7 +43,7 @@
 def cut_ahead(k, p, g, name):
     nc, b = k.nc, CUT_BANKS[g][name]
     at, n = DOWN_BANKS[b]
-    getattr(nc, name).wait_ge(*((p.spent, len(DOWN)) if g == N_GROUPS - 1 else (p.full[g], 1)))
+    getattr(nc, name).wait_ge(*((p.spent, len(DOWN) - 1) if g == N_GROUPS - 1 else (p.full[g], 1)))
     last = copy(nc, name, k.ahead_cut[:, at : at + n, :], bank_view(k.ps[b], n, width=AHEAD))
     if g < len(AHEAD_BANKS):
         last.then_inc(p.ahead_cut[g], 1)
~~~

Data race: the simulator should stop with a RaceCondition on PSUM bank 4 or 5, between a matmul of the last down piece and a vector or scalar copy into ahead_cut or yw.

~~~text
tile_stack_gemma_jetmoe_whisper.py: 52 modules, 3338 lines
E   concourse.bass_interp.WorkerRaceCondition: Worker process crashed during simulation: 1 (exit code 1), 2 (exit code 1), 3 (exit code 1), 4 (exit code 1), 5 (exit code 1), 6 (exit code 1), 7 (exit code 1), 8 (exit code 1)
E   Worker 1 raised bass_rust.PsumBankConflict: PSUM bank conflict (core 0): Activation READ(jetmoe_5_94_3578) and the earlier PE WRITE(jetmoe_5_94_3578) both use PSUM bank 5, partitions 0-31, and nothing orders them: the earlier instruction is PE instruction #4860 and engine Activation is only synchronized with PE instructions through #4850. Two engines may not access one 2048-byte PSUM bank within the same 32-partition quadrant at the same time, reads included and whether or not their bytes overlap (here partitions 0-127 on PE and 0-127 on Activation): the bank is one single-ported RAM per partition and the hardware does not arbitrate. On trn2 the NEFF runs to completion and NRT reports TRAINIUM_NC_ERROR_TYPE_PSUM_COLLISION (NRT_EXEC_COMPLETED_WITH_ERR, code 1004), a colliding read can return corrupted data and a colliding Activation or DVE write is mostly dropped; measured for every pairing of a PE write, an Activation read or write and a DVE read or write in one block, clean across quadrants and across banks. Order the two with a semaphore wait, or put them on different banks. (n
E   Prior Instruction I-7150 :  PE Matmult out=[dt.float32@jetmoe_5_94_3578_set:[[512, 128], [1, 168]]$shape0] in=[dt.bfloat16@jetmoe_hid_3528_set+3024:[[3696, 128], [1, 168]]$shape0, dt.bfloat16@jetmoe_ring0_3544_set+1152:[[4096, 128], [1, 128]]] start_tensor_calc=False stop_tensor_calc=False tile_size=(128, 128) tile_position=(0, 0)  layer=timed_kernel
E   Current Instruction I-7226 : ACT TensorCopy wait:S[step4]>=11 out=[dt.bfloat16@jetmoe_ahead_cut_3555_set+832:[[1024, 128], [1, 192]]] in=[dt.float32@jetmoe_5_94_3578_set:[[512, 128], [170, 3], [1, 64]]]  layer=timed_kernel
E   Prior WRITE AP: PhysicalAccessPattern(ap=[[512, 128], [1, 109]], offset=0, dtype=dt.float32, dynamic_ap_info=None, memref='jetmoe_5_94_3578', memsetref='jetmoe_5_94_3578_set', shape_register=None, bass_ap=None)
E   Current READ AP: PhysicalAccessPattern(ap=[[512, 128], [170, 3], [1, 64]], offset=0, dtype=dt.float32, dynamic_ap_info=None, memref='jetmoe_5_94_3578', memsetref='jetmoe_5_94_3578_set', shape_register=None, bass_ap=None)
E   Prior Instruction Traceback:
E     File "test_sim_stack_gemma_jetmoe_whisper.py", line 1161, in test_tile_stack_gemma_jetmoe_whisper
E       _rtest()
E     File "test_sim_stack_gemma_jetmoe_whisper.py", line 867, in test_tile_stack_gemma_jetmoe_whisper
E       _ret = tile_stack_gemma_jetmoe_whisper_kernel(tc, ins, outs)
E     File "src/main.py:11, in tile_stack_gemma_jetmoe_whisper_kernel
E       schedule__run_layers(common_program__Program(tc, ins, outs, list(SPECS), sbuf, psum))
E     File "src/schedule.py:15, in schedule__run_layers
E       jetmoe_order__routed(j)
E     File "src/jetmoe/order.py:112, in jetmoe_order__routed
E       jetmoe_down__down_section(k, p)
E     File "src/jetmoe/down.py:81, in jetmoe_down__down_section
E       jetmoe_down__down_pieces(k, p, range(jetmoe_config__COMPLETE[0] + 1, len(jetmoe_config__DOWN)), turns)
E     File "src/jetmoe/down.py:39, in jetmoe_down__down_pieces
E       mm = jetmoe_down__down_matmul(k, piece[:, common_base__ts(a * cols + c, common_base__P)], fb, blk)
E     File "src/jetmoe/down.py:14, in jetmoe_down__down_matmul
E       return common_matmul__multiply_used(
E     File "src/common/matmul.py:19, in common_matmul__multiply_used
E       return nc.tensor.matmul(out, lhsT, rhs, skip_group_check=True, **how)
E   Current Instruction Traceback:
E     File "test_sim_stack_gemma_jetmoe_whisper.py", line 1161, in test_tile_stack_gemma_jetmoe_whisper
E       _rtest()
E     File "test_sim_stack_gemma_jetmoe_whisper.py", line 867, in test_tile_stack_gemma_jetmoe_whisper
E       _ret = tile_stack_gemma_jetmoe_whisper_kernel(tc, ins, outs)
E     File "src/main.py:11, in tile_stack_gemma_jetmoe_whisper_kernel
E       schedule__run_layers(common_program__Program(tc, ins, outs, list(SPECS), sbuf, psum))
E     File "src/schedule.py:15, in schedule__run_layers
E       jetmoe_order__routed(j)
E     File "src/jetmoe/order.py:112, in jetmoe_order__routed
E       jetmoe_down__down_section(k, p)
E     File "src/jetmoe/down.py:89, in jetmoe_down__down_section
E       jetmoe_down__cut_ahead(k, p, 2, name)
E     File "src/jetmoe/down.py:47, in jetmoe_down__cut_ahead
E       last = common_evacuate__copy(nc, name, k.ahead_cut[:, at : at + n, :], jetmoe_plan__bank_view(k.ps[b], n, width=jetmoe_config__AHEAD))
E     File "src/common/evacuate.py:5, in common_evacuate__copy
E       return nc.scalar.copy(out, src)
E   (The other workers' errors are in this exception's `raised`, and on stderr.)
1 failed
~~~

## Why

In src/jetmoe/down.py the changed cut_ahead makes the last group wait until p.spent reaches len(DOWN), 12, before vector and scalar copy banks 4 and 5; the other two groups wait for full[g]. With that count the check passed. With 11, worker 1 raised a PsumBankConflict: a scalar copy from bank 5 into ahead_cut, waiting for step4 at 11, was not ordered after an earlier down matmul into that bank. That bears out this wait as one condition of the pass. The runs do not isolate the placing of s_ahead in keep, the later sends and adds, or pair. In these runs, copies out of the down banks held where their wait covered the last matmul into the bank, and failed when the last group's count stopped one piece short.

Read before the verdict: src/common/plan.py:1-76, src/jetmoe/plan.py:1-80, src/jetmoe/order.py:72-151, src/jetmoe/ahead.py:1-75, src/whisper/loads.py:10-68, src/whisper/cross_kv.py:8-87.
